# Will this change to a Trainium2 kernel pass its check?

The kernel runs 3 model parts in a row (siglip, confl, internlm) on the 8 cores of one Trainium2 chip. It is written with Tile and Bass and kept as a source tree under src/, which a build step joins into one file. The check builds it, runs it in the instruction-level simulator with the race detector on, and compares the outputs with a reference. The source before the change passes.

## The change

~~~diff
--- /dev/null
+++ b/src/common/gains.py
@@ -0,0 +1,31 @@
+from concourse import mybir
+ALU = mybir.AluOpType
+NORMS = (("siglip_{}_m", 9), ("confl_{}_f1", 8), ("confl_{}_a", 8), ("confl_{}_c", 8), ("confl_{}_f2", 8))
+FIRST = (0, 9, 17, 25, 33)
+M, F1, A, C, F2 = range(5)
+def load(eng, a, s, ins):
+    for (name, k), lo in zip(NORMS, FIRST):
+        for letter, tile in (("g", "gcol"), ("b", "bcol")):
+            eng.dma_start(out=a[tile][:, lo : lo + k], in_=ins[name.format(letter)].rearrange("(p c) -> p c", c=k)).then_inc(s.norm_in, 16)
+def keep(nc, a, s):
+    nc.vector.wait_ge(s.norm_in, 160)
+    nc.vector.tensor_copy(a["gain"][:, :], a["gcol"][:, :])
+    nc.vector.drain()
+def bias(nc, a, s, norm, ps, w, parts, done=True):
+    t, k, lo = nc.tensor, NORMS[norm][1], FIRST[norm]
+    t.wait_ge(s.norm_in, 160)
+    for j, rows in parts:
+        for c in range(k):
+            x = t.matmul(ps[0:rows, j : j + 1], w(c, j), a["bcol"][:, lo + c : lo + c + 1], start=c == 0, stop=c == k - 1, skip_group_check=True)
+    done and x.then_inc(s.nb_pe, 1)
+def add(nc, s, norm, *pairs):
+    nc.vector.wait_ge(s.nb_pe, norm + 1)
+    for cols, ps in pairs:
+        x = nc.vector.tensor_tensor(cols, ps, cols, ALU.add)
+    x.then_inc(s.nb_dve, 1)
+def scale(nc, a, s, norm, out, w):
+    for c in range(NORMS[norm][1]):
+        g = a["gain"][:, FIRST[norm] + c : FIRST[norm] + c + 1]
+        x = nc.vector.tensor_scalar(out(c), w(c), g, None, ALU.mult)
+    x.then_inc(s.ns_dve, 1)
+
--- a/src/common/own.py
+++ b/src/common/own.py
@@ -8,6 +8,8 @@
 DIRECT = ((0, 3, 4), (0, 2, 3, 4, 5))
 HALVED = (2, 5)
 def place(a, h, k, W):
+    if k < 0:
+        return a.f32(h, W)
     return a.f32(BANK + h, W) if k in DIRECT[h] else a["xown"][:, h, 0:W]
 def ones(a, h, k):
     return (a["selh"], a["selgh"]) if k in DIRECT[h] and k in HALVED else (a["sel"], a["selg"])
@@ -55,12 +57,10 @@
     v.wait_ge(s.own_pe[h], 2 * k + 3)
     v.tensor_scalar(tot[:, 2:3], ps[:, 0:1], ps[:, 0:1], ps[:, 1:2], ALU.mult, ALU.subtract)
     return ps[:, 0:1], rsqrt1(v, tot[:, 2:3], a["nw"][:, h, :])
-def normalize(nc, a, s, h, k, W, gain, bias):
-    v, xn, tmp = nc.vector, a[f"xn{h}"][:, 0:W], a[f"tmp{h}"][:, 0:W]
+def normalize(nc, a, s, h, k, W):
     mean, r = moments(nc, a, s, h, k)
-    v.scalar_tensor_tensor(tmp, place(a, h, k, W), mean, gain, ALU.subtract, ALU.mult)
-    v.drain()
-    v.scalar_tensor_tensor(xn, tmp, r, bias, ALU.mult, ALU.add)
+    nc.vector.drain()
+    nc.vector.tensor_scalar(a[f"xn{h}"][:, 0:W], place(a, h, k, W), mean, r, ALU.subtract, ALU.mult)
     turn(nc, a, s, h, W)
 def turn(nc, a, s, h, W):
     v, xn, K = nc.vector, a[f"xn{h}"][:, 0:W], W // 32
--- a/src/common/plan.py
+++ b/src/common/plan.py
@@ -43,7 +43,7 @@
                 ("iP", F, 128, 2, 129), ("iPz", BF, 128, 2, 2, 2, 64), ("idiag", BF, 128, 2, 128), ("iPT", BF, 128, 2, 64, 2, 2), ("mixI", BF, 128, 2, 128), ("y2o", BF, 128, 256),
                 ("rms1", F, 128, 1), ("rms", F, 128, 1), ("rscale", F, 128, 1))
 def weights():
-    yield chain(86272, 94464, ("normS", BF, 128, 2, 288), ("normL", BF, 128, 10, 256))
+    yield chain(86272, 94464, ("normL", BF, 128, 2, 256), ("gcol", BF, 128, 41), ("bcol", BF, 128, 41), ("gain", F, 128, 41))
     yield chain(94880, 128480, ("sw_qkv", BF, 128, 3, 9, 144), ("sw_o", BF, 128, 2, 1152), ("sw_up", BF, 128, 9, 538), ("sw_down", BF, 128, 5, 1152))
     yield chain(94464, 102656, ("v0", BF, 128, 16, 2, 128))
     yield chain(102656, 110848, ("v1", BF, 128, 16, 2, 128))
@@ -54,6 +54,7 @@
     yield chain(144864, 153056, ("iw_o", BF, 128, 16, 256))
     yield chain(175584, SLAB, ("kTc", BF, 128, 128, 128))
     yield chain(191968, 208352, ("rowT", BF, 1, 2048), ("sg_qkv", BF, 128, 3, 9, 144))
+    yield chain(191968, 201664, ("sg_up", BF, 128, 9, 538))
     yield chain(175584, 191968, ("rowC", BF, 1, 4096))
 def tables():
     for part in (constants, owner, exchange, scratch, weights):
--- a/src/common/sems.py
+++ b/src/common/sems.py
@@ -2,8 +2,8 @@
 at_c at_v at_x con_pool con_dve col_act fin fin1 fin2 fin3 pw_in
 vec_in1 vec_in2 vec_in3 qk_pe qk_dve qk_act v_pe
 v_act v_dve res_pe h1_act h1_dve vec_in cst_dve vec_pe vec_dve rot_pe rot_dve
-rot_act tab_pe tab_dve norm_in row_in glu_pe glu_act glu_dve cv_pe cv_dve cv_tr
-cv_act sent sent0 il_rms il_new il_pt norm_in2 y2_pe y2_act kt_pe kt_act il_pe il_dve il_act il_sq fold_dve il_fold
+rot_act tab_pe tab_dve norm_in glu_pe glu_act glu_dve cv_pe cv_dve cv_tr
+cv_act nb_pe nb_dve ns_dve sent sent0 il_rms il_new il_pt norm_in2 y2_pe y2_act kt_pe kt_act il_pe il_dve il_act il_sq fold_dve il_fold
 fold_pe fold_w fold_k hand_pe y_dve""".split()
 HALVES = ["own_pe", "own_dve", "own_act", "res_in"]
 REMOTE = ["gat0", "gat1", "sct00", "sct01", "sct10", "sct11", "conv", "yout0", "yout1", "yout2", "last", "free", "hello", "rms"]
--- a/src/confl/attn.py
+++ b/src/confl/attn.py
@@ -2,7 +2,7 @@
 from src.common.warm import warm
 from src.confl import chain, plan
 from src.confl.config import D, DH, W
-def run(nc, a, s, stream, n, outs, pieces, k0):
+def run(nc, a, s, stream, n, outs, pieces, k0, behind):
     nc.tensor.wait_ge(s.rot_dve, 7)
     rows = lambda hd: slice(64 * hd, 64 * hd + 64)
     q = lambda hd, t: a["qT"][:, hd, t * 128 : t * 128 + 128]
@@ -15,6 +15,7 @@
     fill = lambda: (warm(nc, a, 5, attention.PV[0][0]), nc.tensor.wait_ge(s.rot_act, 4))
     attention.run(nc, a, s, n, q, k, v, mix, lambda hd: 0.0, DH, 64, fill, {0: [rest], 8: half0[0:2], 9: half0[2:4]})
     mlp.down(out(1), {})
+    behind()
     for h in range(2):
         own.seed(nc, a, s, h, k0, W)
     chain.collect(nc, a, s, 0, k0, 1.0, True)
--- a/src/confl/chain.py
+++ b/src/confl/chain.py
@@ -20,13 +20,12 @@
     v.tensor_copy(x[:, 0:W], new)
     v.drain()
     own.rows(nc, a, s, h, x[:, 0:W])
-def norm(a, n):
-    return a["normL"][:, 2 * n, :], a["normL"][:, 2 * n + 1, :]
-def settle(nc, a, s, h, k, n):
+def settle(nc, a, s, h, k):
     own.average(nc, a, s, h, k)
-    own.normalize(nc, a, s, h, k, W, *norm(a, n))
+    own.normalize(nc, a, s, h, k, W)
 def final(nc, a, s, h, k):
-    v, x, tmp, (gain, bias) = nc.vector, own.place(a, h, k, W), a[f"tmp{h}"][:, 0:W], norm(a, 4)
+    v, x, tmp, gain, bias = nc.vector, own.place(a, h, k, W), a[f"tmp{h}"][:, 0:W], a["normL"][:, 0, :], a["normL"][:, 1, :]
+    v.wait_ge(s.norm_in2, 128)
     mean, r = own.moments(nc, a, s, h, k)
     v.scalar_tensor_tensor(tmp, x, mean, gain, own.ALU.subtract, own.ALU.mult)
     v.drain()
--- a/src/confl/conv.py
+++ b/src/confl/conv.py
@@ -1,5 +1,5 @@
 from concourse import mybir
-from src.common import exchange, mlp, tokens
+from src.common import exchange, gains, mlp, tokens
 from src.common.exchange import ARRIVE
 from src.common.rsqrt import rsqrt
 from src.confl import plan
@@ -9,10 +9,17 @@
 AX = mybir.AxisListType
 GLU = ((0, 1), (2, 3))
 CV = (4, 7, 0, 1)
+def fold(nc, a, s, cols):
+    w = a["cw_pw1"]
+    nc.tensor.wait_ge(s.pw_in, 32)
+    gains.bias(nc, a, s, gains.C, a.f32(7, 2), lambda c, i: w[:, i, c, :], [(i, 128) for i in range(2)])
+    gains.add(nc, s, gains.C, (cols, a.f32(7, 2)))
+    gains.scale(nc, a, s, gains.C, lambda c: w[:, :, c, :], lambda c: w[:, :, c, :])
 def glu(nc, a, s, stream, h, arrived, vec):
     t, hall, w = nc.tensor, a[f"hall{h}"], a["cw_pw1"]
     t.wait_ge(s.gat[h], ARRIVE * arrived)
-    t.wait_ge(s.pw_in, 32)
+    t.wait_ge(s.ns_dve, gains.C + 1)
+    nc.scalar.wait_ge(s.nb_dve, gains.C + 1)
     for i in (1, 0):
         for c in range(K):
             x = t.matmul(a.f32(GLU[h][i], 256), w[:, i, c, :], tokens.half(hall, c), start=c == 0, stop=c == K - 1)
--- a/src/confl/ff.py
+++ b/src/confl/ff.py
@@ -1,9 +1,21 @@
 from concourse import mybir
-from src.common import mlp
+from src.common import gains, mlp
 from src.confl.config import D, FF, K
 ACT = mybir.ActivationFunctionType
+def fold(nc, a, s, stream, f, norm, bank, load, cols):
+    w = a[f"cw_{f}up"]
+    tiles = w[:, :, :].rearrange("p c (q m) -> p c m q", m=len(FF))
+    nc.tensor.wait_ge(*stream.at(load))
+    gains.bias(nc, a, s, norm, a.f32(bank, 4), lambda c, m: tiles[:, c, m, :], list(enumerate(FF)))
+    def rest():
+        gains.add(nc, s, norm, (cols, a.f32(bank, 4)))
+        gains.scale(nc, a, s, norm, lambda c: w[:, c, :], lambda c: w[:, c, :])
+    return rest
 def up(nc, a, s, stream, h, f, n, arrived, bias, load, hooks):
     cols = a[f"cw_{f}up"][:, :, :].rearrange("p c (q m) -> p c m q", m=len(FF))
+    norm = {"f1": gains.F1, "f2": gains.F2}[f]
+    nc.tensor.wait_ge(s.ns_dve, norm + 1)
+    nc.scalar.wait_ge(s.nb_dve, norm + 1)
     mlp.up(nc, a, s, h, n, K, lambda c, m: cols[:, c, m, :], FF, ACT.Silu, lambda m: bias[:, m : m + 1], arrived, stream.at(load), hooks)
 def down(nc, a, s, stream, h, f, n, pieces, load, hooks, later=None):
     lhs = lambda m, u: a[f"hid{h}"][:, m, u * 128 : u * 128 + 128]
--- a/src/confl/plan.py
+++ b/src/confl/plan.py
@@ -1,9 +1,9 @@
 from concourse import bass
+from src.common.vectors import spread
 from src.confl.config import TAPS
 (F1UP, F1DOWN, WQ, WK, WV, WO, COS, SIN, B_F1, B_O, PW2, B_PW2, B_F2, F2UP, F2DOWN) = range(20, 35)
 PIDS = 2
 ROW = {"b_f1down": (B_F1, 4), "b_o": (B_O, 5), "b_pw2": (B_PW2, 6), "b_f2down": (B_F2, 7)}
-NORM = ("f1", "a", "c", "f2", "out")
 def vectors(vec, row, ins):
     g = lambda n: ins[f"confl_{n}"]
     for n in ("b_f1up", "b_f2up"):
@@ -37,15 +37,9 @@
     for i in range(2):
         src = rows(ins["confl_w_pw1"], 8)[:, :, bass.ds(pid * 128 + 1024 * i, 128)]
         nc.sync.dma_start(out=a["cw_pw1"][:, i, :, :], in_=src).then_inc(s.pw_in, 16)
-def norm_rows(nc, s, ins, rows):
-    for i, n in enumerate(NORM):
-        for j in range(2):
-            nc.gpsimd.dma_start(out=rows[2 * i + j, :], in_=ins["confl_" + ("g_", "b_")[j] + n]).then_inc(s.row_in, 16)
-def norms(nc, a, s, rows):
-    nc.sync.wait_ge(s.row_in, 160)
-    for g in range(4):
-        src = rows[:, 256 * g : 256 * g + 256].unsqueeze(0).broadcast_to([32, 10, 256])
-        nc.sync.dma_start(out=a["normL"][32 * g : 32 * g + 32, :, :], in_=src).then_inc(s.norm_in2, 16)
+def load_norm(nc, a, s, ins):
+    for i, n in enumerate(("g_out", "b_out")):
+        spread(nc.sync, a["normL"][:, i, :], ins[f"confl_{n}"], s.norm_in2)
 def load_last(eng, a, stream, ins, which):
     name, k = ("f2up", 8) if which == F2UP else ("f2down", 4)
     stream.load(eng, which, a[f"cw_{name}"][:, :, :], rows(ins[f"confl_w_{name}"], k))
--- a/src/confl/qkv.py
+++ b/src/confl/qkv.py
@@ -1,5 +1,5 @@
 from concourse import mybir
-from src.common import mlp, tokens
+from src.common import gains, mlp, tokens
 from src.common.exchange import ARRIVE
 from src.confl import plan
 from src.confl.config import K, SCALE
@@ -8,6 +8,14 @@
 ACC, SWAP, VT = (0, 1, 4), (7, 2), (3, 5)
 ORDER = ((0, 1), (1, 0))
 SWAPPED = (3, 5)
+def fold(nc, a, s, stream, cols):
+    w = a["cw_qkv"]
+    mlp.free(nc, s, 2)
+    for i in range(3):
+        nc.tensor.wait_ge(*stream.at(plan.WQ + i))
+    gains.bias(nc, a, s, gains.A, a.f32(2, 3), lambda c, i: w[:, i, c, :], [(i, 128) for i in range(3)])
+    gains.add(nc, s, gains.A, (cols, a.f32(2, 3)))
+    gains.scale(nc, a, s, gains.A, lambda c: w[:, :, c, :], lambda c: w[:, :, c, :])
 def project(nc, a, s, stream, h, arrived, vec):
     t, v, hall, w = nc.tensor, nc.vector, a[f"hall{h}"], a["cw_qkv"]
     cols = slice(h * 256, h * 256 + 256)
@@ -29,6 +37,8 @@
         mlp.free(nc, s, SWAP[i])
         t.wait_ge(s.rot_dve, 4 * h + (ORDER[h].index(i) + 1))
         t.matmul(a.f32(SWAP[i], 256), a["swap"][:, :], (a["qraw"], a["kraw"])[i][:, cols], start=True, stop=True).then_inc(s.rot_pe, 1)
+    t.wait_ge(s.ns_dve, gains.A + 1)
+    nc.scalar.wait_ge(s.nb_dve, gains.A + 1)
     t.wait_ge(s.gat[h], ARRIVE * arrived)
     first, second = ORDER[h]
     part(first, 1)
--- a/src/confl/tables.py
+++ b/src/confl/tables.py
@@ -32,5 +32,4 @@
 def loaded(nc, s, stream):
     for i, _ in plan.ROW.values():
         nc.tensor.wait_ge(*stream.at(i))
-    nc.vector.wait_ge(s.norm_in2, 64)
 
--- a/src/prologue.py
+++ b/src/prologue.py
@@ -1,10 +1,10 @@
-from src.common import consts, exchange, vectors
+from src.common import consts, exchange, gains, vectors
 from src.common.exchange import ARRIVE
 from src.confl import plan as cplan
 from src.internlm import plan as iplan
 from src.siglip import entry, qkv
 from src.siglip import plan as splan
-def first(nc, a, s, stream, ins, vs, vc, vt, rows):
+def first(nc, a, s, stream, ins, vs, vc, vt):
     pid = nc.scalar.partition_id()
     entry.load(nc, a, s, ins, pid)
     splan.vectors(vs, ins)
@@ -12,7 +12,6 @@
     splan.load(nc, a, stream, ins)
     consts.make(nc, a, s)
     exchange.prepare(nc, s)
-    cplan.norm_rows(nc, s, ins, rows)
     cplan.vectors(vc, vt, ins)
     iplan.vectors(vc, vt, ins)
     cplan.vectors_pid(vc, ins, pid)
@@ -32,10 +31,10 @@
 def small(nc, a, s, stream, ins):
     for eng in (nc.scalar, nc.gpsimd):
         eng.wait_ge(s.gat[1], ARRIVE)
-    splan.load_norm(nc, a, s, ins)
+    gains.load(nc.gpsimd, a, s, ins)
     splan.load_rows(nc, a, stream, ins)
     cplan.load_rows(nc, a, stream, ins)
-def bulk(nc, a, s, stream, ins, rows, pid):
+def bulk(nc, a, s, stream, ins, pid):
     wait = lambda sem, n: nc.sync.wait_ge(sem, ARRIVE * n)
     keys = lambda *r: iplan.keys(nc.sync, a, stream, ins, range(*r))
     values = lambda *r: iplan.values(nc.sync, a, stream, ins, range(*r))
@@ -48,32 +47,33 @@
     wait(s.sct[1][1], 1)
     keys(0, 1)
     wait(s.gat[1], 2)
-    cplan.norms(nc, a, s, rows)
+    keys(1, 2)
     wait(s.sct[0][1], 2)
-    keys(1, 3)
-    values(2, 3)
+    keys(2, 3)
+    cplan.load(nc, a, stream, ins, cplan.WQ)
     wait(s.sct[1][1], 2)
-    cplan.load(nc, a, stream, ins, cplan.WQ)
     keys(3, 5)
     wait(s.sct[0][1], 3)
-    keys(5, 6)
+    keys(5, 7)
     wait(s.gat[1], 4)
     cplan.load_gated(nc, a, s, ins, pid)
     iplan.weights(nc.sync, a, stream, ins)
     values(0, 2)
+    cplan.load_norm(nc, a, s, ins)
     wait(s.sct[1][1], 4)
-    keys(6, 7)
+    keys(7, 8)
     wait(s.gat[1], 5)
     cplan.load_last(nc.sync, a, stream, ins, cplan.F2UP)
+    values(2, 3)
+    wait(s.conv, 1)
+    cplan.load_last(nc.sync, a, stream, ins, cplan.F2DOWN)
+    wait(s.sct[1][1], 5)
+    iplan.last(nc.sync, a, stream, ins)
+    wait(s.gat[0], 6)
     values(3, 4)
-    wait(s.conv, 1)
-    keys(7, 8)
-    wait(s.sct[1][1], 5)
-    cplan.load_last(nc.sync, a, stream, ins, cplan.F2DOWN)
     wait(s.sct[1][1], 6)
     values(4, 5)
     wait(s.gat[1], 7)
-    iplan.last(nc.sync, a, stream, ins)
     values(5, 8)
 def columns(nc, a, s, vs, vt, vc):
     ps = a.f32(7, vs.w)
--- a/src/schedule.py
+++ b/src/schedule.py
@@ -1,6 +1,6 @@
 from concourse import mybir
 from src import prologue
-from src.common import exchange, mlp, outputs, own, plan, vectors
+from src.common import exchange, gains, mlp, outputs, own, plan, vectors
 from src.common.arena import Arena
 from src.common.exchange import ARRIVE
 from src.common.sems import Sems
@@ -23,48 +23,51 @@
     key = lambda c: keys.chunk(nc, a, s, stream, c, (4, 7))
     got = lambda h, k, factor, seeded=False: chain.collect(nc, a, s, h, k, factor, seeded)
     take = lambda h: chain.handover(nc, a, s, h, 1, 288)
-    go = lambda h, k, n: chain.settle(nc, a, s, h, k, n)
+    go = lambda h, k: chain.settle(nc, a, s, h, k)
     out = lambda h, k: own.launch(nc, a, s, h, k, 256)
     keep = lambda h, k: own.save(nc, a, s, h, k, 256)
     sattn.run(nc, a, s, stream)
     table(nc, a, ACT.Gelu_apprx_tanh, 0)
-    warm(nc, a, 5, 4)
     schain.settle(nc, a, s, 0)
+    gains.add(nc, s, gains.M, (S("b_up")[:, 0:4], a.f32(7, 4)), (S("b_up")[0:26, 4:5], a.f32(7, 5)[0:26, 4:5]))
     own.launch(nc, a, s, 0, 0, 288)
     own.save(nc, a, s, 0, 0, 288)
     schain.collect(nc, a, s, 1)
-    warm(nc, a, 4, 4)
+    fold1 = ff.fold(nc, a, s, stream, "f1", gains.F1, 4, cplan.F1UP, C("b_f1up")[:, 0:4])
+    warm(nc, a, 3, 2)
     schain.settle(nc, a, s, 1)
     own.launch(nc, a, s, 1, 0, 288)
     own.save(nc, a, s, 1, 0, 288)
-    warm(nc, a, 7, 4)
-    up_bias = a["vecS"][:, vs.col["b_up"] : vs.col["b_up"] + 4], S("b_up_t")
+    fold1()
+    warm(nc, a, 7, 2)
+    up_bias = S("b_up")[:, 0:5]
     sff.up(nc, a, s, stream, 0, up_bias, {})
     tables.loaded(nc, s, stream)
     tables.expand(nc, a, s, stream, a["taps"])
     cqkv.clear(nc, a, s)
     sff.down(nc, a, s, stream, 0, {})
-    sff.up(nc, a, s, stream, 1, up_bias, {3: lambda: take(0), 4: lambda: go(0, 1, 0)})
+    sff.up(nc, a, s, stream, 1, up_bias, {3: lambda: take(0), 4: lambda: go(0, 1)})
     sff.down(nc, a, s, stream, 1, {1: lambda: out(0, 1)})
     table(nc, a, ACT.Silu, 1)
     tables.turn(nc, a, s)
     warm(nc, a, 3, 4)
     up1 = lambda h, hooks: ff.up(nc, a, s, stream, h, "f1", 10 + 4 * h, 3, C("b_f1up"), cplan.F1UP, hooks)
     down1 = lambda h, hooks: ff.down(nc, a, s, stream, h, "f1", 10 + 4 * h, (24 + 4 * h, 20 + 4 * h, 4), cplan.F1DOWN, hooks)
-    up1(0, {2: lambda: take(1), 3: lambda: go(1, 1, 0)})
+    up1(0, {2: lambda: take(1), 3: lambda: go(1, 1)})
     down1(0, {0: lambda: out(1, 1)})
     nc.tensor.wait_ge(s.tab_dve, 3)
     key(0)
+    cqkv.fold(nc, a, s, stream, C("b_q")[:, 0:3])
     nc.tensor.wait_ge(s.up_act, 14)
-    warm(nc, a, 9, 0)
-    up1(1, {2: lambda: got(0, 2, 0.5), 3: lambda: go(0, 2, 1)})
+    warm(nc, a, 5, 0)
+    up1(1, {2: lambda: got(0, 2, 0.5), 3: lambda: go(0, 2)})
     down1(1, {})
     nc.gpsimd.wait_ge(s.sct[1][1], ARRIVE * 3)
     out(0, 2)
     own.seed(nc, a, s, 1, 2, 256)
     key(1)
     got(1, 2, 0.5, True)
-    go(1, 2, 1)
+    go(1, 2)
     nc.tensor.wait_ge(s.kt_act, 4)
     warm(nc, a, 10, 0)
     cqkv.project(nc, a, s, stream, 0, 4, C1)
@@ -76,14 +79,14 @@
     cqkv.rotate(nc, a, s, 1)
     keep(1, 2)
     outputs.send(nc, s, s.yout0, *((full[0], a[f"y0_{h}"][:, :], h) for h in range(2)))
-    attn.run(nc, a, s, stream, 8, 4, (32, 28, 4), 3)
+    attn.run(nc, a, s, stream, 8, 4, (32, 28, 4), 3, lambda: conv.fold(nc, a, s, C("b_u")[:, 0:2]))
     table(nc, a, ACT.Sigmoid, 3)
-    go(0, 3, 2)
+    go(0, 3)
     out(0, 3)
     key(2)
     keep(0, 3)
     got(1, 3, 1.0, True)
-    go(1, 3, 2)
+    go(1, 3)
     out(1, 3)
     keep(1, 3)
     for b in range(4):
@@ -104,10 +107,11 @@
     conv.norm(nc, a, s, C1)
     for j, h in enumerate((1, 0)):
         conv.project(nc, a, s, stream, h, (40 + 4 * j, 32 + 2 * j, 8 + 2 * j), {})
+    ff.fold(nc, a, s, stream, "f2", gains.F2, 2, cplan.F2UP, C("b_f2up")[:, 0:4])()
     nc.tensor.wait_ge(s.cv_dve, 4)
     for h in (1, 0):
         got(h, 4, 1.0, True)
-        go(h, 4, 3)
+        go(h, 4)
         out(h, 4)
         for c in (5, 6) if h else ():
             key(c)
@@ -158,13 +162,12 @@
     vs, vc, vt = vectors.Vectors(), vectors.Vectors(), vectors.Vectors()
     rows = (outs[0], outs[1][0:256, :], outs[1][256:512, :])
     full = [nc.dram_tensor(f"full{i}", list(o.shape), BF) for i, o in enumerate(rows)]
-    norms = nc.dram_tensor("norms", [10, 1024], BF)
-    done = {(s.fin, 1): [full[0][:, :]], (s.fin1, 1): [full[2][:, :]], (s.fin3, 1): [full[1][:, :]], (s.fin2, 1): a.listed(None, range(8)) + [norms[:, :]]}
+    done = {(s.fin, 1): [full[0][:, :]], (s.fin1, 1): [full[2][:, :]], (s.fin3, 1): [full[1][:, :]], (s.fin2, 1): a.listed(None, range(8))}
     with tc.tile_critical(name="layers", done=done):
-        pid = prologue.first(nc, a, s, stream, ins, vs, vc, vt, norms[:, :])
+        pid = prologue.first(nc, a, s, stream, ins, vs, vc, vt)
         start.run(nc, a, s, stream, a["vecS"][:, vs.col["b_q"] :], lambda: prologue.first_columns(nc, a, s, vs), lambda: prologue.columns(nc, a, s, vs, vt, vc),
                   lambda: prologue.small(nc, a, s, stream, ins))
-        prologue.bulk(nc, a, s, stream, ins, norms[:, :], pid)
+        prologue.bulk(nc, a, s, stream, ins, pid)
         blocks(nc, a, s, stream, vs, vc, full)
         tail(nc, a, s, full)
         mix.values(nc, a, s, stream)
--- a/src/siglip/attn.py
+++ b/src/siglip/attn.py
@@ -1,5 +1,5 @@
-from src.common import attention, mlp
-from src.siglip import chain, plan, qkv
+from src.common import attention, gains, mlp
+from src.siglip import chain, ff, plan, qkv
 from src.siglip.config import D, DH
 def run(nc, a, s, stream):
     q = lambda hd, t: a["qT"][:, hd, t * 128 : t * 128 + 128]
@@ -24,7 +24,11 @@
     attention.run(nc, a, s, 0, q, k, v, mix, lambda hd: a["qkvb"][0:DH, 4 + hd : 5 + hd], DH, 0, fill, {0: [values], 1: [rest], 8: half0[0:3], 9: half0[3:6]})
     mlp.down(project(nc, a, s, stream, 1), {})
     chain.loaded(nc, s, stream)
-    chain.collect(nc, a, s, 0)
+    gains.keep(nc, a, s)
+    nc.vector.wait_ge(*stream.at(plan.UP))
+    gains.scale(nc, a, s, gains.M, lambda c: a["sg_up"][:, c, :], lambda c: a["sw_up"][:, c, :])
+    chain.collect(nc, a, s, 0, lambda: ff.fold(nc, a, s, stream, (0, 1), False))
+    ff.fold(nc, a, s, stream, (2, 3, 4), True)
 def project(nc, a, s, stream, h):
     lhs = lambda m, u: a["mixT"][:, m, h * 256 + u * 128 : h * 256 + u * 128 + 128]
     ready = [(s.at_x, 2 * h + 1), (s.at_x, 2 * h + 2)]
--- a/src/siglip/chain.py
+++ b/src/siglip/chain.py
@@ -4,12 +4,12 @@
 def loaded(nc, s, stream):
     for load in (plan.BO, plan.BD):
         nc.tensor.wait_ge(*stream.at(load))
-    nc.vector.wait_ge(s.norm_in, 128)
-def collect(nc, a, s, h):
+def collect(nc, a, s, h, before=lambda: None):
     own.seed(nc, a, s, h, 0, W)
+    before()
     own.total(nc, a, s, h, 0, W)
     own.update(nc, a, s, h, 0, W)
 def settle(nc, a, s, h):
     own.average(nc, a, s, h, 0)
-    own.normalize(nc, a, s, h, 0, W, a["normS"][:, 0, :], a["normS"][:, 1, :])
+    own.normalize(nc, a, s, h, 0, W)
 
--- a/src/siglip/entry.py
+++ b/src/siglip/entry.py
@@ -1,7 +1,6 @@
-from concourse import bass, mybir
+from concourse import bass
 from src.common import own
 from src.siglip.config import W
-ALU = mybir.AluOpType
 def load(nc, a, s, ins, pid):
     for t in range(4):
         src = ins["siglip_x"][bass.ds(pid * 16 + 128 * t, 16), :]
@@ -16,11 +15,7 @@
     nc.vector.wait_ge(s.res_pe, h + 1)
     own.rows(nc, a, s, h, a.f32(h, W))
 def settle(nc, a, s, h):
-    v = nc.vector
-    mean, r = own.moments(nc, a, s, h, -1)
-    v.drain()
-    v.tensor_scalar(a[f"xn{h}"][:, :], a.f32(h, W), mean, r, ALU.subtract, ALU.mult)
-    own.turn(nc, a, s, h, W)
+    own.normalize(nc, a, s, h, -1, W)
 def residual(nc, a):
     for h in range(2):
         nc.vector.tensor_copy(a["xown"][:, h, 0:W], a.f32(h, W))
--- a/src/siglip/ff.py
+++ b/src/siglip/ff.py
@@ -1,12 +1,19 @@
 from concourse import mybir
-from src.common import mlp
+from src.common import gains, mlp
 from src.siglip import plan
 from src.siglip.config import D, FF, K
 ACT = mybir.ActivationFunctionType
+def columns(w):
+    cols = w[:, :, 0:512].rearrange("p c (q m) -> p c m q", m=4)
+    return lambda c, m: cols[:, c, m, :] if m < 4 else w[:, c, 512:538]
+def fold(nc, a, s, stream, parts, done):
+    nc.tensor.wait_ge(*stream.at(plan.UP))
+    gains.bias(nc, a, s, gains.M, a.f32(7, 5), columns(a["sw_up"]), [(m, FF[m]) for m in parts], done)
 def up(nc, a, s, stream, h, bias, hooks):
-    cols = a["sw_up"][:, :, 0:512].rearrange("p c (q m) -> p c m q", m=4)
-    w = lambda c, m: cols[:, c, m, :] if m < 4 else a["sw_up"][:, c, 512:538]
-    mlp.up(nc, a, s, h, 5 * h, K, w, FF, ACT.Gelu_apprx_tanh, lambda m: bias[0][:, m : m + 1] if m < 4 else bias[1][:, 0:1], 2, stream.at(plan.UP), hooks)
+    w = columns(a["sg_up"])
+    nc.tensor.wait_ge(s.ns_dve, 1)
+    nc.scalar.wait_ge(s.nb_dve, 1)
+    mlp.up(nc, a, s, h, 5 * h, K, w, FF, ACT.Gelu_apprx_tanh, lambda m: bias[:, m : m + 1], 2, stream.at(plan.UP), hooks)
 def down(nc, a, s, stream, h, hooks):
     lhs = lambda m, u: a[f"hid{h}"][0 : FF[m], m, u * 128 : u * 128 + 128]
     ready = [(s.up_act, 5 * h + m + 1) for m in range(5)]
--- a/src/siglip/plan.py
+++ b/src/siglip/plan.py
@@ -1,4 +1,3 @@
-from src.common.vectors import spread
 from src.siglip.config import DH
 WQ, WK, WV, BO, BD, UP, DOWN, DOWN_T, WO = range(9)
 FIRST = 2
@@ -19,9 +18,6 @@
 def load_rows(nc, a, stream, ins):
     for i, n in ((BO, "b_o"), (BD, "b_down")):
         stream.load(nc.scalar, i, a["brow"][:, i - BO, :], ins[f"siglip_{n}"].rearrange("(g w) -> g w", g=4))
-def load_norm(nc, a, s, ins):
-    for i, n in enumerate(("g_m", "b_m")):
-        spread(nc.gpsimd, a["normS"][:, i, :], ins[f"siglip_{n}"], s.norm_in)
 def load_rest(nc, a, s, stream, ins):
     g = lambda n: ins[f"siglip_{n}"]
     put = lambda i, out, in_: stream.load(nc.sync, i, out, in_)
~~~

## Review

The change places gcol, bcol, gain and sg_up in the weight slab, folds norm gains into weights, and reorders the bulk loads. Which tiles in src/common/plan.py lie on bytes 86272 to 94464 and 191968 to 201664, and how are chains of tiles placed there?

~~~text
$ cat -n src/common/plan.py | sed -n '1,75p'
1	from concourse import mybir
2	BF, F = mybir.dt.bfloat16, mybir.dt.float32
3	SLAB = 208896
4	def chain(o, end, *items):
5	    out = {}
6	    for name, dtype, *shape in items:
7	        n = 4 if dtype == F else 2
8	        for s in shape[1:]:
9	            n *= s
10	        out[name] = (o, shape, dtype)
11	        o += -(-n // 32) * 32
12	    assert o <= end, (items[0][0], o, end)
13	    return out
14	def constants():
15	    yield chain(0, 2176, ("ident", BF, 128, 128), ("sel", BF, 128, 2, 32), ("gsum", F, 128, 128), ("selg", BF, 4, 128),
16	                ("perm", BF, 128, 128), ("fold", F, 128, 32), ("ident32", F, 128, 128), ("junk", F, 128, 8), ("ones", F, 128, 1), ("parity", F, 128, 2))
17	    yield chain(208352, 208896, ("ones1", F, 1, 128), ("eps", F, 1, 2, 2))
18	    yield chain(2176, 11072, ("biasA", BF, 128, 9), ("gainA", F, 128, 9), ("vecS", F, 128, 64),
19	                ("vecC", F, 128, 64), ("taps", F, 128, 17), ("brow", BF, 4, 8, 288), ("qkvb", F, 128, 6))
20	def owner():
21	    both = lambda name, dtype, n: ((name + "0", dtype, 128, n), (name + "1", dtype, 128, n))
22	    yield chain(11072, 22528, ("xown", F, 128, 2, 288), *both("xn", BF, 288), *both("tmp", F, 288),
23	                *both("hsend", BF, 288), ("st", F, 128, 2, 6), ("mv", F, 128, 2, 2), ("tot", F, 128, 2, 4), ("nw", F, 128, 2, 8),
24	                *both("y0_", BF, 288), *both("y1_", BF, 256), ("y2", BF, 128, 256),
25	                ("selh", BF, 128, 2, 32), ("selgh", BF, 4, 128))
26	def exchange():
27	    both = lambda name, *shape: ((name + "0", BF, *shape), (name + "1", BF, *shape))
28	    yield chain(22528, 55296, *both("hall", 128, 8, 288), *both("part", 128, 2, 1152), *both("recv", 128, 2, 1152), *both("hid", 128, 5, 256))
29	    yield chain(50176, 55296, ("y2all", BF, 128, 8, 256))
30	    yield chain(31744, 40960, ("h1", BF, 128, 9, 512))
31	    yield chain(50176, 55296, ("x64", BF, 64, 1152))
32	def scratch():
33	    yield chain(55296, 67776, ("qT", BF, 128, 2, 512), ("kT", BF, 128, 2, 512), ("V", BF, 128, 4, 144), ("P", BF, 128, 3, 512),
34	                ("PT", BF, 128, 2, 512), ("mixT", BF, 128, 2, 512), ("sm", F, 128, 4, 4))
35	    yield chain(55296, 67776, ("rowS", BF, 1, 5632))
36	    yield chain(67776, 86272, ("cs", BF, 128, 2, 4, 32), ("cexp", BF, 128, 8, 128), ("cosT", BF, 128, 512), ("sinT", BF, 128, 512),
37	                ("swap", BF, 128, 128), ("diag", BF, 128, 15, 128), ("uT", BF, 128, 526), ("qraw", BF, 128, 512), ("kraw", BF, 128, 512),
38	                ("vraw", BF, 128, 2, 256), ("rt", F, 128, 2, 256), ("sig", F, 128, 2, 256), ("cst", F, 128, 4, 6), ("cmv", F, 128, 4, 2),
39	                ("csq", F, 128, 2, 4), ("ctot", F, 128, 2, 4), ("cstall", F, 128, 8, 8), ("cn", BF, 128, 4, 128))
40	    yield chain(68288, 70336, ("inverse", BF, 128, 3, 128))
41	    yield chain(67776, 86272, ("it1", F, 128, 256), ("it2", F, 128, 128), ("rot", F, 128, 128), ("prod", F, 128, 256), ("vT", BF, 128, 128),
42	                ("vN", BF, 128, 128), ("qI", BF, 128, 128, 2), ("sT", F, 128, 256), ("im", F, 128, 6), ("isum", F, 128, 10),
43	                ("iP", F, 128, 2, 129), ("iPz", BF, 128, 2, 2, 2, 64), ("idiag", BF, 128, 2, 128), ("iPT", BF, 128, 2, 64, 2, 2), ("mixI", BF, 128, 2, 128), ("y2o", BF, 128, 256),
44	                ("rms1", F, 128, 1), ("rms", F, 128, 1), ("rscale", F, 128, 1))
45	def weights():
46	    yield chain(86272, 94464, ("normS", BF, 128, 2, 288), ("normL", BF, 128, 10, 256))
47	    yield chain(94880, 128480, ("sw_qkv", BF, 128, 3, 9, 144), ("sw_o", BF, 128, 2, 1152), ("sw_up", BF, 128, 9, 538), ("sw_down", BF, 128, 5, 1152))
48	    yield chain(94464, 102656, ("v0", BF, 128, 16, 2, 128))
49	    yield chain(102656, 110848, ("v1", BF, 128, 16, 2, 128))
50	    yield chain(112096, 128480, ("v2", BF, 128, 16, 2, 128), ("v3", BF, 128, 16, 2, 128))
51	    yield chain(128480, 175584, ("cw_f1up", BF, 128, 8, 512), ("cw_f1down", BF, 128, 4, 1024), ("cw_qkv", BF, 128, 3, 8, 128), ("cw_o", BF, 128, 1, 1024),
52	                ("cw_pw1", BF, 128, 2, 8, 128), ("cw_pw2", BF, 128, 1, 1024), ("cw_f2up", BF, 128, 8, 512), ("cw_f2down", BF, 128, 4, 1024))
53	    yield chain(128480, 144864, ("iw_q", BF, 128, 16, 256), ("iw_k", BF, 128, 16, 128), ("iw_v", BF, 128, 16, 128))
54	    yield chain(144864, 153056, ("iw_o", BF, 128, 16, 256))
55	    yield chain(175584, SLAB, ("kTc", BF, 128, 128, 128))
56	    yield chain(191968, 208352, ("rowT", BF, 1, 2048), ("sg_qkv", BF, 128, 3, 9, 144))
57	    yield chain(175584, 191968, ("rowC", BF, 1, 4096))
58	def tables():
59	    for part in (constants, owner, exchange, scratch, weights):
60	        yield from part()
~~~

The diff places sg_up at 191968 inside kTc (175584 to 208352), over bytes of rowT and sg_qkv; 41 columns sit in gcol, bcol and gain. Hazards: key chunks loaded over sg_up, rowT or sg_qkv still read, PSUM banks 7 and 2, semaphore counts, load queue order. In which order does src/prologue.py issue rows, key loads and value loads?

~~~text
$ cat -n src/prologue.py | sed -n '1,80p'
1	from src.common import consts, exchange, vectors
2	from src.common.exchange import ARRIVE
3	from src.confl import plan as cplan
4	from src.internlm import plan as iplan
5	from src.siglip import entry, qkv
6	from src.siglip import plan as splan
7	def first(nc, a, s, stream, ins, vs, vc, vt, rows):
8	    pid = nc.scalar.partition_id()
9	    entry.load(nc, a, s, ins, pid)
10	    splan.vectors(vs, ins)
11	    vectors.load(nc.sync, vs, a["rowS"], s.vec_in, slice(splan.FIRST))
12	    splan.load(nc, a, stream, ins)
13	    consts.make(nc, a, s)
14	    exchange.prepare(nc, s)
15	    cplan.norm_rows(nc, s, ins, rows)
16	    cplan.vectors(vc, vt, ins)
17	    iplan.vectors(vc, vt, ins)
18	    cplan.vectors_pid(vc, ins, pid)
19	    vectors.load(nc.sync, vs, a["rowS"], s.vec_in1, slice(splan.FIRST, None))
20	    vectors.load(nc.sync, vt, a["rowT"], s.vec_in3)
21	    vectors.load(nc.sync, vc, a["rowC"], s.vec_in2, slice(-cplan.PIDS))
22	    vectors.load(nc.scalar, vc, a["rowC"], s.vec_in2, slice(-cplan.PIDS, None))
23	    here = nc.sync.partition_id()
24	    nc.tensor.wait_ge(s.con_dve, 1)
25	    return here
26	def first_columns(nc, a, s, vs):
27	    ps = a.f32(7, vs.w)
28	    vectors.columns(nc, a, vs, a["rowS"], ps, (s.vec_in, 16 * splan.FIRST), s.vec_pe, slice(0, 18))
29	    nc.scalar.wait_ge(s.vec_pe, 1)
30	    nc.scalar.copy(a["biasA"][:, :], ps[:, 0:9])
31	    nc.scalar.copy(a["gainA"][:, :], ps[:, 9:18]).then_inc(s.col_act, 1)
32	def small(nc, a, s, stream, ins):
33	    for eng in (nc.scalar, nc.gpsimd):
34	        eng.wait_ge(s.gat[1], ARRIVE)
35	    splan.load_norm(nc, a, s, ins)
36	    splan.load_rows(nc, a, stream, ins)
37	    cplan.load_rows(nc, a, stream, ins)
38	def bulk(nc, a, s, stream, ins, rows, pid):
39	    wait = lambda sem, n: nc.sync.wait_ge(sem, ARRIVE * n)
40	    keys = lambda *r: iplan.keys(nc.sync, a, stream, ins, range(*r))
41	    values = lambda *r: iplan.values(nc.sync, a, stream, ins, range(*r))
42	    wait(s.gat[1], 1)
43	    splan.load_rest(nc, a, s, stream, ins)
44	    cplan.load_first(nc, a, stream, ins)
45	    cplan.load(nc, a, stream, ins, cplan.WO)
46	    cplan.load(nc, a, stream, ins, cplan.PW2)
47	    nc.sync.wait_ge(s.vec_pe, 4)
48	    wait(s.sct[1][1], 1)
49	    keys(0, 1)
50	    wait(s.gat[1], 2)
51	    cplan.norms(nc, a, s, rows)
52	    wait(s.sct[0][1], 2)
53	    keys(1, 3)
54	    values(2, 3)
55	    wait(s.sct[1][1], 2)
56	    cplan.load(nc, a, stream, ins, cplan.WQ)
57	    keys(3, 5)
58	    wait(s.sct[0][1], 3)
59	    keys(5, 6)
60	    wait(s.gat[1], 4)
61	    cplan.load_gated(nc, a, s, ins, pid)
62	    iplan.weights(nc.sync, a, stream, ins)
63	    values(0, 2)
64	    wait(s.sct[1][1], 4)
65	    keys(6, 7)
66	    wait(s.gat[1], 5)
67	    cplan.load_last(nc.sync, a, stream, ins, cplan.F2UP)
68	    values(3, 4)
69	    wait(s.conv, 1)
70	    keys(7, 8)
71	    wait(s.sct[1][1], 5)
72	    cplan.load_last(nc.sync, a, stream, ins, cplan.F2DOWN)
73	    wait(s.sct[1][1], 6)
74	    values(4, 5)
75	    wait(s.gat[1], 7)
76	    iplan.last(nc.sync, a, stream, ins)
77	    values(5, 8)
78	def columns(nc, a, s, vs, vt, vc):
79	    ps = a.f32(7, vs.w)
80	    nc.tensor.wait_ge(s.col_act, 1)
~~~

src/prologue.py lines 42 to 77 put every bulk load on the sync queue; key chunk 1 now waits for gat[1] and chunk 2 for sct[0][1], both before chunks 4, 5 and 6, which share bytes with sg_up. The fold of f1 leaves sums in bank 4 and that of siglip in bank 7. Which banks does src/common/mlp.py write, and which waits free them?

~~~text
$ cat -n src/common/mlp.py | sed -n '1,70p'
1	from concourse import mybir
2	from src.common import exchange, tokens
3	from src.common.exchange import ARRIVE
4	ACT = mybir.ActivationFunctionType
5	def up(nc, a, s, h, n, K, w, sizes, func, bias, arrived, loaded, hooks):
6	    t, hall, hid = nc.tensor, a[f"hall{h}"], a[f"hid{h}"]
7	    t.wait_ge(s.gat[h], ARRIVE * arrived)
8	    t.wait_ge(*loaded)
9	    for m, rows in enumerate(sizes):
10	        ps = a.f32((n + m) % 2, 256)
11	        free(nc, s, (n + m) % 2)
12	        if n + m > 1:
13	            t.wait_ge(s.up_act, n + m - 1)
14	        for c in range(K):
15	            i = t.matmul(ps[0:rows, :], w(c, m), tokens.half(hall, c), start=c == 0, stop=c == K - 1)
16	        i.then_inc(s.up_pe, 1)
17	        nc.scalar.wait_ge(s.up_pe, n + m + 1)
18	        nc.scalar.activation(hid[0:rows, m, :], ps[0:rows, :], func, bias=bias(m)[0:rows, 0:1]).then_inc(s.up_act, 1)
19	        hooks.get(m, lambda: None)()
20	def pieces(D):
21	    return [(u, lo, min(512, D - lo)) for u in range(2) for lo in range(0, D, 512)]
22	def free(nc, s, bank):
23	    if bank in s.pieces:
24	        nc.tensor.wait_ge(*s.pieces.pop(bank))
25	def steps(nc, a, s, h, n, D, lhs, sizes, w, ready, loaded, dve=(), later=None, banks=(2, 3)):
26	    t, part, count = nc.tensor, a[f"part{h}"], len(pieces(D)) // 2
27	    def copied(q):
28	        mine = sum(p in dve for p in range(q))
29	        return n[1] + q - mine, n[2] + mine
30	    def step(q, u, lo, cols):
31	        if q == 0:
32	            t.wait_ge(*loaded)
33	        bank = banks[(n[0] + q) % len(banks)]
34	        free(nc, s, bank)
35	        ps, on_dve = a.f32(bank, cols), q in dve
36	        s.pieces[bank] = (s.dn_dve, copied(q + 1)[1]) if on_dve else (s.dn_act, copied(q + 1)[0])
37	        for m, rows in enumerate(sizes):
38	            if q == 0 or (u == 1 and lo == 0):
39	                t.wait_ge(*ready[m] if q == 0 else ready[-1])
40	            i = t.matmul(ps, lhs(m, u), w[0:rows, m, lo : lo + cols], start=m == 0, stop=m == len(sizes) - 1)
41	        i.then_inc(s.dn_pe, 1)
42	        eng = nc.vector if on_dve else nc.scalar
43	        eng.wait_ge(s.dn_pe, n[0] + q + 1)
44	        out = part[:, u, lo : lo + cols]
45	        (eng.tensor_copy(out, ps) if on_dve else eng.copy(out, ps)).then_inc(s.dn_dve if on_dve else s.dn_act, 1)
46	        if q % count == count - 1:
47	            send = lambda: scatter(nc, a, s, h, u, D, copied(q + 1))
48	            send() if later is None else later.append(send)
49	    return [lambda q=q, p=p: step(q, *p) for q, p in enumerate(pieces(D))]
50	def down(todo, hooks):
51	    for q, step in enumerate(todo):
52	        step()
53	        hooks.get(q, lambda: None)()
54	def scatter(nc, a, s, h, u, D, copies):
55	    nc.gpsimd.wait_ge(s.dn_act, copies[0])
56	    nc.gpsimd.wait_ge(s.dn_dve, copies[1])
57	    exchange.scatter(nc, s, a[f"recv{h}"][:, u : u + 1, 0:D], a[f"part{h}"][:, u : u + 1, 0:D], s.sct[h][u])
~~~

In which order does src/schedule.py place the keys and the halves, and what do S and C return?

~~~text
$ cat -n src/schedule.py | sed -n '14,93p'
14	from src.siglip import attn as sattn
15	from src.siglip import chain as schain
16	from src.siglip import ff as sff
17	from src.siglip import start
18	ACT = mybir.ActivationFunctionType
19	BF = mybir.dt.bfloat16
20	def blocks(nc, a, s, stream, vs, vc, full):
21	    S, C = (lambda n: a["vecS"][:, vs.col[n] :]), (lambda n: a["vecC"][:, vc.col[n] :])
22	    C1 = lambda n: C(n)[:, 0:1]
23	    key = lambda c: keys.chunk(nc, a, s, stream, c, (4, 7))
24	    got = lambda h, k, factor, seeded=False: chain.collect(nc, a, s, h, k, factor, seeded)
25	    take = lambda h: chain.handover(nc, a, s, h, 1, 288)
26	    go = lambda h, k, n: chain.settle(nc, a, s, h, k, n)
27	    out = lambda h, k: own.launch(nc, a, s, h, k, 256)
28	    keep = lambda h, k: own.save(nc, a, s, h, k, 256)
29	    sattn.run(nc, a, s, stream)
30	    table(nc, a, ACT.Gelu_apprx_tanh, 0)
31	    warm(nc, a, 5, 4)
32	    schain.settle(nc, a, s, 0)
33	    own.launch(nc, a, s, 0, 0, 288)
34	    own.save(nc, a, s, 0, 0, 288)
35	    schain.collect(nc, a, s, 1)
36	    warm(nc, a, 4, 4)
37	    schain.settle(nc, a, s, 1)
38	    own.launch(nc, a, s, 1, 0, 288)
39	    own.save(nc, a, s, 1, 0, 288)
40	    warm(nc, a, 7, 4)
41	    up_bias = a["vecS"][:, vs.col["b_up"] : vs.col["b_up"] + 4], S("b_up_t")
42	    sff.up(nc, a, s, stream, 0, up_bias, {})
43	    tables.loaded(nc, s, stream)
44	    tables.expand(nc, a, s, stream, a["taps"])
45	    cqkv.clear(nc, a, s)
46	    sff.down(nc, a, s, stream, 0, {})
47	    sff.up(nc, a, s, stream, 1, up_bias, {3: lambda: take(0), 4: lambda: go(0, 1, 0)})
48	    sff.down(nc, a, s, stream, 1, {1: lambda: out(0, 1)})
49	    table(nc, a, ACT.Silu, 1)
50	    tables.turn(nc, a, s)
51	    warm(nc, a, 3, 4)
52	    up1 = lambda h, hooks: ff.up(nc, a, s, stream, h, "f1", 10 + 4 * h, 3, C("b_f1up"), cplan.F1UP, hooks)
53	    down1 = lambda h, hooks: ff.down(nc, a, s, stream, h, "f1", 10 + 4 * h, (24 + 4 * h, 20 + 4 * h, 4), cplan.F1DOWN, hooks)
54	    up1(0, {2: lambda: take(1), 3: lambda: go(1, 1, 0)})
55	    down1(0, {0: lambda: out(1, 1)})
56	    nc.tensor.wait_ge(s.tab_dve, 3)
57	    key(0)
58	    nc.tensor.wait_ge(s.up_act, 14)
59	    warm(nc, a, 9, 0)
60	    up1(1, {2: lambda: got(0, 2, 0.5), 3: lambda: go(0, 2, 1)})
61	    down1(1, {})
62	    nc.gpsimd.wait_ge(s.sct[1][1], ARRIVE * 3)
63	    out(0, 2)
64	    own.seed(nc, a, s, 1, 2, 256)
65	    key(1)
66	    got(1, 2, 0.5, True)
67	    go(1, 2, 1)
68	    nc.tensor.wait_ge(s.kt_act, 4)
69	    warm(nc, a, 10, 0)
70	    cqkv.project(nc, a, s, stream, 0, 4, C1)
71	    out(1, 2)
72	    cqkv.rotate(nc, a, s, 0)
73	    warm(nc, a, 4, 5)
74	    cqkv.project(nc, a, s, stream, 1, 4, C1)
75	    table(nc, a, ACT.Exp, 2)
76	    cqkv.rotate(nc, a, s, 1)
77	    keep(1, 2)
78	    outputs.send(nc, s, s.yout0, *((full[0], a[f"y0_{h}"][:, :], h) for h in range(2)))
79	    attn.run(nc, a, s, stream, 8, 4, (32, 28, 4), 3)
80	    table(nc, a, ACT.Sigmoid, 3)
81	    go(0, 3, 2)
82	    out(0, 3)
83	    key(2)
84	    keep(0, 3)
85	    got(1, 3, 1.0, True)
86	    go(1, 3, 2)
87	    out(1, 3)
88	    keep(1, 3)
89	    for b in range(4):
90	        mlp.free(nc, s, b)
91	    warm(nc, a, 5, 2)
92	    conv.glu(nc, a, s, stream, 0, 5, C1)
93	    warm(nc, a, 4, 2)
~~~

src/common/mlp.py line 10 takes banks 0 and 1 and line 33 by default banks 2 and 3, with free popping the wait of lines 22 to 24; S and C in src/schedule.py line 21 return slices from the named column onward. Which banks do rows, average, turn and total of src/common/own.py write, and does bank 7 or 4 lie among them?

~~~text
$ cat -n src/common/own.py | sed -n '1,80p'
1	from concourse import mybir
2	from src.common import exchange
3	from src.common.exchange import ARRIVE
4	from src.common.rsqrt import rsqrt1
5	ALU = mybir.AluOpType
6	BANK = 5
7	BIAS = (0, 1, 4, 5, 6, 7)
8	DIRECT = ((0, 3, 4), (0, 2, 3, 4, 5))
9	HALVED = (2, 5)
10	def place(a, h, k, W):
11	    return a.f32(BANK + h, W) if k in DIRECT[h] else a["xown"][:, h, 0:W]
12	def ones(a, h, k):
13	    return (a["selh"], a["selgh"]) if k in DIRECT[h] and k in HALVED else (a["sel"], a["selg"])
14	def stat(a, h):
15	    return a.bank[BANK + h][:, 500:502]
16	def epsilon(nc, a, h, k, first):
17	    return nc.tensor.matmul(stat(a, h), a["ones1"][:, :], a["eps"][:, int(k > 0), :], start=first, stop=False, skip_group_check=True)
18	def seed(nc, a, s, h, k, W):
19	    t, ps, direct = nc.tensor, a.f32(BANK + h, W), k in DIRECT[h]
20	    t.wait_ge(s.own_dve[h], 2 * k + 2)
21	    t.wait_ge(s.own_act[h], sum(j < k for j in DIRECT[h]))
22	    if direct:
23	        t.matmul(ps, a["ident32"][:, :], a["xown"][:, h, 0:W], start=True, stop=False, skip_group_check=True)
24	    epsilon(nc, a, h, k, not direct)
25	    t.matmul(ps, ones(a, h, k)[1][:, :], a["brow"][:, BIAS[k], 0:W], start=False, stop=False, skip_group_check=True)
26	def total(nc, a, s, h, k, W):
27	    t, ps, recv, sel = nc.tensor, a.f32(BANK + h, W), a[f"recv{h}"], ones(a, h, k)[0]
28	    for u in range(2):
29	        t.wait_ge(s.sct[h][u], ARRIVE * (k + 1))
30	        for g in range(4):
31	            i = t.matmul(ps[32 * g : 32 * g + 32, :], sel[:, u, :], recv[:, u, g * W : g * W + W], start=False, stop=u == 1, skip_group_check=True)
32	    i.then_inc(s.own_pe[h], 1)
33	def add(nc, a, s, h, k, W, factor):
34	    v, x = nc.vector, a["xown"][:, h, 0:W]
35	    v.drain()
36	    v.wait_ge(s.own_pe[h], 2 * k + 2)
37	    if k not in DIRECT[h]:
38	        v.scalar_tensor_tensor(x, a.f32(BANK + h, W), factor, x, ALU.mult, ALU.add)
39	        v.drain()
40	def update(nc, a, s, h, k, W, factor=1.0):
41	    add(nc, a, s, h, k, W, factor)
42	    rows(nc, a, s, h, place(a, h, k, W))
43	def rows(nc, a, s, h, x):
44	    v, st, mv = nc.vector, a["st"][:, h, :], a["mv"][:, h, :]
45	    v.bn_stats(st, x)
46	    v.drain()
47	    v.bn_aggr(mv, st)
48	    v.drain()
49	    v.scalar_tensor_tensor(mv[:, 1:2], mv[:, 0:1], mv[:, 0:1], mv[:, 1:2], ALU.mult, ALU.add).then_inc(s.own_dve[h], 1)
50	def average(nc, a, s, h, k):
51	    nc.tensor.wait_ge(s.own_dve[h], 2 * k + 3)
52	    nc.tensor.matmul(stat(a, h), a["gsum"][:, :], a["mv"][:, h, :], start=False, stop=True, skip_group_check=True).then_inc(s.own_pe[h], 1)
53	def moments(nc, a, s, h, k):
54	    v, ps, tot = nc.vector, stat(a, h), a["tot"][:, h, :]
55	    v.wait_ge(s.own_pe[h], 2 * k + 3)
56	    v.tensor_scalar(tot[:, 2:3], ps[:, 0:1], ps[:, 0:1], ps[:, 1:2], ALU.mult, ALU.subtract)
57	    return ps[:, 0:1], rsqrt1(v, tot[:, 2:3], a["nw"][:, h, :])
58	def normalize(nc, a, s, h, k, W, gain, bias):
59	    v, xn, tmp = nc.vector, a[f"xn{h}"][:, 0:W], a[f"tmp{h}"][:, 0:W]
60	    mean, r = moments(nc, a, s, h, k)
61	    v.scalar_tensor_tensor(tmp, place(a, h, k, W), mean, gain, ALU.subtract, ALU.mult)
62	    v.drain()
63	    v.scalar_tensor_tensor(xn, tmp, r, bias, ALU.mult, ALU.add)
64	    turn(nc, a, s, h, W)
65	def turn(nc, a, s, h, W):
66	    v, xn, K = nc.vector, a[f"xn{h}"][:, 0:W], W // 32
67	    v.drain()
68	    v.transpose(a[f"hsend{h}"][:, 0:W].rearrange("p (c t) -> p c t", c=K), xn.rearrange("p (q c) -> p c q", c=K)).then_inc(s.own_dve[h], 1)
69	def save(nc, a, s, h, k, W):
70	    nc.scalar.wait_ge(s.own_dve[h], 2 * k + 4)
71	    nc.scalar.copy(a["xown"][:, h, 0:W], place(a, h, k, W)).then_inc(s.own_act[h], 1)
72	def launch(nc, a, s, h, k, W, hold=True):
73	    nc.gpsimd.wait_ge(s.own_dve[h], 2 * k + 4)
74	    exchange.gather(nc, s, a[f"hall{h}"][:, :, 0:W], a[f"hsend{h}"][:, 0:W], s.gat[h])
75	    if hold:
76	        exchange.sent(nc, s)
~~~

src/common/own.py lines 6 and 11 keep its sums in banks 5 and 6, so banks 7 and 4 are untouched there; lines 66 to 68 show features as partition times K plus column, with K = W // 32, the order in which gains.load lays out its k columns. In src/confl/qkv.py, how do the banks of project, its biases and SCALE treat a weight sum added to b_q, and does clear touch bank 2?

~~~text
$ cat -n src/confl/qkv.py | sed -n '1,75p'
1	from concourse import mybir
2	from src.common import mlp, tokens
3	from src.common.exchange import ARRIVE
4	from src.confl import plan
5	from src.confl.config import K, SCALE
6	ALU = mybir.AluOpType
7	ACT = mybir.ActivationFunctionType
8	ACC, SWAP, VT = (0, 1, 4), (7, 2), (3, 5)
9	ORDER = ((0, 1), (1, 0))
10	SWAPPED = (3, 5)
11	def project(nc, a, s, stream, h, arrived, vec):
12	    t, v, hall, w = nc.tensor, nc.vector, a[f"hall{h}"], a["cw_qkv"]
13	    cols = slice(h * 256, h * 256 + 256)
14	    def part(i, n):
15	        t.wait_ge(*stream.at(plan.WQ + i))
16	        if h:
17	            t.wait_ge(*((s.rot_dve, 1), (s.rot_dve, 2), (s.rot_act, 1))[i])
18	        for c in range(K):
19	            x = t.matmul(a.f32(ACC[i], 256), w[:, i, c, :], tokens.half(hall, c), start=c == 0, stop=c == K - 1)
20	        x.then_inc(s.rot_pe, 1)
21	        if i < 2:
22	            v.wait_ge(s.rot_pe, 6 * h + n)
23	            raw = a["qraw"] if i == 0 else a["kraw"]
24	            v.tensor_scalar(raw[:, cols], a.f32(ACC[i], 256), vec("b_k" if i else "b_q"), 1.0 if i else SCALE, ALU.add, ALU.mult).then_inc(s.rot_dve, 1)
25	        else:
26	            nc.scalar.wait_ge(s.rot_pe, 6 * h + n)
27	            nc.scalar.activation(a["vraw"][:, h, :], a.f32(ACC[2], 256), ACT.Identity, bias=vec("b_v")).then_inc(s.rot_act, 1)
28	    def swap(i):
29	        mlp.free(nc, s, SWAP[i])
30	        t.wait_ge(s.rot_dve, 4 * h + (ORDER[h].index(i) + 1))
31	        t.matmul(a.f32(SWAP[i], 256), a["swap"][:, :], (a["qraw"], a["kraw"])[i][:, cols], start=True, stop=True).then_inc(s.rot_pe, 1)
32	    t.wait_ge(s.gat[h], ARRIVE * arrived)
33	    first, second = ORDER[h]
34	    part(first, 1)
35	    part(second, 2)
36	    swap(first)
37	    part(2, 4)
38	    swap(second)
39	    mlp.free(nc, s, VT[h])
40	    t.wait_ge(s.rot_act, 2 * h + 1)
41	    for u in range(2):
42	        x = t.transpose(a.b16(VT[h], 256)[:, u * 128 : u * 128 + 128], a["vraw"][:, h, u * 128 : u * 128 + 128], a["ident"][:, :])
43	    x.then_inc(s.rot_pe, 1)
44	def clear(nc, a, s):
45	    nc.vector.wait_ge(s.at_s, 8)
46	    nc.vector.memset(a["qT"][64:128, 0, :], 0.0)
47	    nc.vector.memset(a["qT"][0:64, 1, :], 0.0)
48	def rotate(nc, a, s, h):
49	    v, cols = nc.vector, slice(h * 256, h * 256 + 256)
50	    for n, i in enumerate(ORDER[h]):
51	        raw, dst = ((a["qraw"], a["qT"]), (a["kraw"], a["kT"]))[i]
52	        t1 = a["rt"][:, i, :]
53	        v.wait_ge(s.rot_pe, 6 * h + SWAPPED[n])
54	        v.tensor_tensor(t1, a.f32(SWAP[i], 256), a["sinT"][:, cols], ALU.mult)
55	        v.tensor_tensor(raw[:, cols], raw[:, cols], a["cosT"][:, cols], ALU.mult)
56	        v.drain()
57	        if i:
58	            v.tensor_tensor(dst[:, 0, cols], raw[:, cols], t1, ALU.add).then_inc(s.rot_dve, 1)
59	        else:
60	            v.tensor_tensor(dst[0:64, 0, cols], raw[0:64, cols], t1[0:64, :], ALU.add)
61	            v.tensor_tensor(dst[64:128, 1, cols], raw[64:128, cols], t1[64:128, :], ALU.add).then_inc(s.rot_dve, 1)
62	    nc.scalar.wait_ge(s.rot_pe, 6 * h + 6)
63	    nc.scalar.copy(a["V"][:, 2 * h : 2 * h + 2, 0:128], a.b16(VT[h], 256).rearrange("p (u e) -> p u e", u=2)).then_inc(s.rot_act, 1)
~~~

In src/confl/qkv.py line 24 adds b_q before SCALE, so an unscaled sum fits; swap and VT use banks 7, 2, 3 and 5, and clear touches no bank. Open: who fills vecS and vecC, is that ordered before an add on the vector engine, and do b_up and b_up_t, b_q, b_k and b_v, b_u and its gate stand in adjacent columns?

~~~text
$ grep -rnE 'vecS"|vecC"|vec_pe|vec_dve|col_act|"b_(up|up_t|q|k|v|u|g|f1up|f2up)"|b_pw1|vec\.add|\.col\[|self\.w|b_f2up' src
src/prologue.py:28:    vectors.columns(nc, a, vs, a["rowS"], ps, (s.vec_in, 16 * splan.FIRST), s.vec_pe, slice(0, 18))
src/prologue.py:29:    nc.scalar.wait_ge(s.vec_pe, 1)
src/prologue.py:31:    nc.scalar.copy(a["gainA"][:, :], ps[:, 9:18]).then_inc(s.col_act, 1)
src/prologue.py:47:    nc.sync.wait_ge(s.vec_pe, 4)
src/prologue.py:80:    nc.tensor.wait_ge(s.col_act, 1)
src/prologue.py:81:    vectors.columns(nc, a, vs, a["rowS"], ps, (s.vec_in1, 16 * (len(vs.loads) - splan.FIRST)), s.vec_pe, slice(18, None))
src/prologue.py:82:    vectors.keep(nc, ps, a["vecS"][:, 0 : vs.w], (s.vec_pe, 2), s.vec_dve)
src/prologue.py:83:    for i, (vec, row, sem, out) in enumerate(((vt, "rowT", s.vec_in3, "taps"), (vc, "rowC", s.vec_in2, "vecC"))):
src/prologue.py:85:        vectors.columns(nc, a, vec, a[row], ps, (sem, 16 * len(vec.loads)), s.vec_pe)
src/prologue.py:86:        vectors.keep(nc, ps, a[out][:, 0 : vec.w], (s.vec_pe, 3 + i), s.vec_dve)
src/prologue.py:88:        eng.wait_ge(s.vec_dve, 3)
src/schedule.py:21:    S, C = (lambda n: a["vecS"][:, vs.col[n] :]), (lambda n: a["vecC"][:, vc.col[n] :])
src/schedule.py:41:    up_bias = a["vecS"][:, vs.col["b_up"] : vs.col["b_up"] + 4], S("b_up_t")
src/schedule.py:52:    up1 = lambda h, hooks: ff.up(nc, a, s, stream, h, "f1", 10 + 4 * h, 3, C("b_f1up"), cplan.F1UP, hooks)
src/schedule.py:116:    up2 = lambda j, h, hooks: ff.up(nc, a, s, stream, h, "f2", 18 + 4 * j, 6, C("b_f2up"), cplan.F2UP, hooks)
src/schedule.py:165:        start.run(nc, a, s, stream, a["vecS"][:, vs.col["b_q"] :], lambda: prologue.first_columns(nc, a, s, vs), lambda: prologue.columns(nc, a, s, vs, vt, vc),
src/internlm/plan.py:8:        vec.add(f"ilm_g{t}", ins["internlm_g_a"][1024 * t : 1024 * t + 1024], 8)
src/common/split.py:6:confl_b_dw confl_b_f2up""".split()
src/common/plan.py:18:    yield chain(2176, 11072, ("biasA", BF, 128, 9), ("gainA", F, 128, 9), ("vecS", F, 128, 64),
src/common/plan.py:19:                ("vecC", F, 128, 64), ("taps", F, 128, 17), ("brow", BF, 4, 8, 288), ("qkvb", F, 128, 6))
src/common/vectors.py:3:        self.n, self.w, self.col, self.loads, self.cuts = 0, 0, {}, [], []
src/common/vectors.py:6:        self.col[name] = self.w
src/common/vectors.py:11:                self.cuts += [(self.w, self.n + b * m + c, m // k, k, p) for p in starts]
src/common/vectors.py:12:                self.w += 1
src/common/sems.py:2:at_c at_v at_x con_pool con_dve col_act fin fin1 fin2 fin3 pw_in
src/common/sems.py:4:v_act v_dve res_pe h1_act h1_dve vec_in cst_dve vec_pe vec_dve rot_pe rot_dve
src/confl/plan.py:9:    for n in ("b_f1up", "b_f2up"):
src/confl/plan.py:10:        vec.add(n, g(n), 4)
src/confl/plan.py:11:    for n in ("b_q", "b_k", "b_v", "g_dw", "b_dw"):
src/confl/plan.py:12:        vec.add(n, g(n))
src/confl/plan.py:15:    for i, n in enumerate(("b_u", "b_gate")):
src/confl/plan.py:16:        vec.add(n, ins["confl_b_pw1"][bass.ds(pid * 128 + 1024 * i, 128)])
src/confl/conv.py:24:    nc.vector.scalar_tensor_tensor(a["uT"][:, 7 + 256 * h : 263 + 256 * h], a.f32(GLU[h][0], 256), vec("b_u"), a["sig"][:, h, :], ALU.add, ALU.mult).then_inc(s.glu_dve, 1)
src/confl/qkv.py:24:            v.tensor_scalar(raw[:, cols], a.f32(ACC[i], 256), vec("b_k" if i else "b_q"), 1.0 if i else SCALE, ALU.add, ALU.mult).then_inc(s.rot_dve, 1)
src/confl/qkv.py:27:            nc.scalar.activation(a["vraw"][:, h, :], a.f32(ACC[2], 256), ACT.Identity, bias=vec("b_v")).then_inc(s.rot_act, 1)
src/siglip/plan.py:8:        vec.add(n, g(n), 9)
src/siglip/plan.py:9:    for n in ("b_q", "b_k", "b_v"):
src/siglip/plan.py:10:        vec.add(n, g(n), 1, 2)
src/siglip/plan.py:11:    vec.add("b_up", g("b_up")[0:512], 4)
src/siglip/plan.py:12:    vec.add("b_up_t", g("b_up")[512:538])
(43 lines in all)
~~~

What do the load and at lines of the stream class, of src/internlm/plan.py and of src/common/exchange.py say on ARRIVE and on the tiles that last and keys fill?

~~~text
$ grep -rnE 'class Stream|def (load|at|keys|values|last|weights|gather|scatter|arrive|load_rest|load_first|load_gated)\b|self\.(sems|count|n|where|sem|at_|pos)|ARRIVE =|iw_o|kTc|stream\.load\(|remote|pieces =' src
src/internlm/mix.py:17:def scatter(nc, a, s):
src/internlm/mix.py:20:def values(nc, a, s, stream):
src/internlm/mix.py:40:def gather(nc, a, s):
src/internlm/mix.py:52:        x = t.matmul(ps, a["hall0"][:, r, g * 128 : g * 128 + 128], a["iw_o"][:, k, :], start=False, stop=k == 15, skip_group_check=True)
src/internlm/spread.py:17:    nc.gpsimd.remote_dma_broadcast_einops(a["rms"][:, :], a["rms1"][16:32, :], remote_sem=s.rms, local_sem=s.sent, repeat="R i f -> S (R i) f")
src/internlm/plan.py:11:def keys(eng, a, stream, ins, chunks):
src/internlm/plan.py:14:        stream.load(eng, KEY[c], a["kTc"][:, KB * c : KB * c + KB, :].rearrange("p b e -> p (b e)"), src[c, :, :])
src/internlm/plan.py:15:def values(eng, a, stream, ins, chunks):
src/internlm/plan.py:21:            stream.load(eng, VAL[c] + 100 * (1 - z), out, src[z])
src/internlm/plan.py:22:def weights(eng, a, stream, ins):
src/internlm/plan.py:26:            stream.load(eng, W[2 * i + t], a[f"iw_{n}"][:, 8 * t : 8 * t + 8, :], src)
src/internlm/plan.py:27:def last(eng, a, stream, ins):
src/internlm/plan.py:28:    stream.load(eng, WO, a["iw_o"][:, :, :], ins["internlm_w_o"].rearrange("(k p) n -> p k n", p=128))
src/internlm/scores.py:21:        x = t.matmul(out[:, b, :], a["kTc"][:, b, :], a["qI"][:, b, :], start=b == 0, stop=b == B - 1, skip_group_check=True)
src/internlm/keys.py:5:    t, out = nc.tensor, a["kTc"][:, plan.KB * c : plan.KB * c + plan.KB, :]
src/common/outputs.py:14:            nc.gpsimd.remote_dma(out, src, remote_sem=sem, local_sem=s.sent0, pid=to.pnc, routing_id=to.rid, dma_engine_mask=ENGINES)
src/common/outputs.py:21:        nc.gpsimd.remote_dma(every[:, rank, :], src, remote_sem=sem, local_sem=s.sent0, pid=to.pnc, routing_id=to.rid, dma_engine_mask=ENGINES)
src/common/arena.py:8:        self.nc = nc
src/common/arena.py:10:        self.base, self.nbytes = nc.lookup_mloc(slab).addr, nbytes
src/common/arena.py:16:            assert offset % 32 == 0 and offset + need <= self.nbytes, (name, offset, need)
src/common/arena.py:18:            self.t[name] = self.nc.alloc_sbuf_tensor_at(name, shape, dtype, offset=self.base + offset)
src/common/stream.py:2:class Stream:
src/common/stream.py:5:    def at(self, key):
src/common/stream.py:8:    def load(self, eng, key, out, in_):
src/common/mlp.py:54:def scatter(nc, a, s, h, u, D, copies):
src/common/plan.py:45:def weights():
src/common/plan.py:54:    yield chain(144864, 153056, ("iw_o", BF, 128, 16, 256))
src/common/plan.py:55:    yield chain(175584, SLAB, ("kTc", BF, 128, 128, 128))
src/common/vectors.py:3:        self.n, self.w, self.col, self.loads, self.cuts = 0, 0, {}, [], []
src/common/vectors.py:7:        self.loads.append((self.n, n, ap))
src/common/vectors.py:11:                self.cuts += [(self.w, self.n + b * m + c, m // k, k, p) for p in starts]
src/common/vectors.py:13:        self.n += n
src/common/vectors.py:14:def load(eng, vec, row, sem, part=slice(None)):
src/common/exchange.py:1:ARRIVE = 16
src/common/exchange.py:2:def gather(nc, s, out, src, sem):
src/common/exchange.py:4:    return nc.gpsimd.remote_dma_broadcast_einops(out, src, remote_sem=sem, local_sem=s.sent, repeat="R p f -> S p R f")
src/common/exchange.py:5:def scatter(nc, s, out, src, sem):
src/common/exchange.py:7:    return nc.gpsimd.remote_dma_broadcast_einops(out, src, remote_sem=sem, local_sem=s.sent, rearrange="R (S i) u f -> S (R i) u f")
src/common/exchange.py:10:    nc.gpsimd.remote_sem_update_broadcast(s.hello, s.sent, release=[])
src/common/sems.py:19:        self.pieces = {}
(69 lines in all)
~~~

Columns b_up and b_up_t, b_q to b_v, and b_u and b_gate are added in neighbouring order, and vectors.keep signals vec_dve; the grep gave only signatures of Stream. New hazard: the f2 fold writes bank 2 with no mlp.free after conv.project. Which banks does conv.project in src/confl/conv.py use, and on which engines are they copied?

~~~text
$ cat -n src/confl/conv.py | sed -n '10,85p'
10	GLU = ((0, 1), (2, 3))
11	CV = (4, 7, 0, 1)
12	def glu(nc, a, s, stream, h, arrived, vec):
13	    t, hall, w = nc.tensor, a[f"hall{h}"], a["cw_pw1"]
14	    t.wait_ge(s.gat[h], ARRIVE * arrived)
15	    t.wait_ge(s.pw_in, 32)
16	    for i in (1, 0):
17	        for c in range(K):
18	            x = t.matmul(a.f32(GLU[h][i], 256), w[:, i, c, :], tokens.half(hall, c), start=c == 0, stop=c == K - 1)
19	        x.then_inc(s.glu_pe, 1)
20	    nc.scalar.wait_ge(s.glu_pe, 2 * h + 1)
21	    nc.scalar.activation(a["sig"][:, h, :], a.f32(GLU[h][1], 256), ACT.Sigmoid, bias=vec("b_gate")).then_inc(s.glu_act, 1)
22	    nc.vector.wait_ge(s.glu_act, h + 1)
23	    nc.vector.wait_ge(s.glu_pe, 2 * h + 2)
24	    nc.vector.scalar_tensor_tensor(a["uT"][:, 7 + 256 * h : 263 + 256 * h], a.f32(GLU[h][0], 256), vec("b_u"), a["sig"][:, h, :], ALU.add, ALU.mult).then_inc(s.glu_dve, 1)
25	def taps(nc, a, s):
26	    p, v = nc.tensor, nc.vector
27	    for t in range(4):
28	        p.wait_ge(s.glu_dve, 2 if t else 1)
29	        for j in range(TAPS):
30	            x = p.matmul(a.f32(CV[t], 128), a["uT"][:, t * 128 + j : t * 128 + j + 128], a["diag"][:, j, :], start=j == 0, stop=j == TAPS - 1)
31	        x.then_inc(s.cv_pe, 1)
32	        v.wait_ge(s.cv_pe, t + 1)
33	        v.bn_stats(a["cst"][:, t, :], a.f32(CV[t], 128))
34	        v.drain()
35	        v.bn_aggr(a["cmv"][:, t, :], a["cst"][:, t, :])
36	    mv, sq = a["cmv"], a["csq"][:, 0, :]
37	    v.drain()
38	    v.tensor_tensor(sq, mv[:, :, 0], mv[:, :, 0], ALU.mult)
39	    v.drain()
40	    v.tensor_tensor(mv[:, :, 1], mv[:, :, 1], sq, ALU.add).then_inc(s.cst_dve, 1)
41	    nc.gpsimd.wait_ge(s.cst_dve, 1)
42	    exchange.gather(nc, s, a["cstall"][:, :, :], mv[:, :, :].rearrange("p t z -> p (t z)"), s.conv)
43	def norm(nc, a, s, vec):
44	    v, tot, sq = nc.vector, a["ctot"], a["csq"][:, 0, :]
45	    v.wait_ge(s.conv, ARRIVE)
46	    v.tensor_reduce(tot[:, :, :], a["cstall"][:, :, :].rearrange("p r (t z) -> p z t r", z=2), AX.X, ALU.add)
47	    v.drain()
48	    v.tensor_scalar(tot[:, :, :], tot[:, :, :], 0.125, None, ALU.mult)
49	    v.drain()
50	    v.tensor_tensor(sq, tot[:, 0, :], tot[:, 0, :], ALU.mult)
51	    v.drain()
52	    v.scalar_tensor_tensor(tot[:, 1, :], sq, EPS, tot[:, 1, :], ALU.subtract, ALU.subtract)
53	    rs = rsqrt(v, tot[:, 1, :], a["csq"])
54	    v.drain()
55	    for n, t in enumerate((2, 3, 0, 1)):
56	        h = t // 2
57	        v.tensor_scalar(a["cn"][:, t, :], a.f32(CV[t], 128), tot[:, 0, t : t + 1], rs[:, t : t + 1], ALU.subtract, ALU.mult).then_inc(s.cv_dve, 1)
58	        nc.tensor.wait_ge(s.cv_dve, n + 1)
59	        nc.tensor.transpose(a.b16(2 + h, 256)[:, (t % 2) * 128 : (t % 2) * 128 + 128], a["cn"][:, t, :], a["ident"][:, :]).then_inc(s.cv_tr, 1)
60	        if t % 2:
61	            nc.scalar.wait_ge(s.cv_tr, n + 1)
62	            nc.scalar.activation(a["mixT"][:, 0, h * 256 : h * 256 + 256], a.b16(2 + h, 256), ACT.Silu, bias=vec("b_dw"), scale=vec("g_dw")).then_inc(s.cv_act, 1)
63	def project(nc, a, s, stream, h, pieces, hooks):
64	    lhs = lambda m, u: a["mixT"][:, 0, h * 256 + u * 128 : h * 256 + u * 128 + 128]
65	    mlp.down(mlp.steps(nc, a, s, h, pieces, D, lhs, [128], a["cw_pw2"], [(s.cv_act, 2 - h)], stream.at(plan.PW2), (1, 3), banks=CV), hooks)
~~~

conv.project uses banks 4, 7, 0 and 1 (line 65), and its h = 0 half waits cv_act 2, after the line 62 read of bank 2, so the f2 fold has bank 2 clear. Open: the siglip fold and conv.fold write bank 7 after attention, f1 writes bank 4. Which banks does src/common/attention.py use, and who reads them?

~~~text
$ cat -n src/common/attention.py | sed -n '1,75p'
1	from concourse import mybir
2	ALU = mybir.AluOpType
3	ACT = mybir.ActivationFunctionType
4	AX = mybir.AxisListType
5	COMBOS = 8
6	SCORES = (0, 1, 3)
7	PV = ((2, 2), (4, 7))
8	def score(nc, a, s, n, i, q, k):
9	    if n + i > 2:
10	        nc.tensor.wait_ge(s.at_e, n + i - 2)
11	    nc.tensor.matmul(a.f32(SCORES[i % 3]), q(i % 2, i // 2), k(i % 2), start=True, stop=True).then_inc(s.at_s, 1)
12	def peak(nc, a, s, n, i):
13	    nc.vector.wait_ge(s.at_s, n + i + 1)
14	    nc.vector.tensor_reduce(a["sm"][:, i % 4, 0:1], a.f32(SCORES[i % 3]), AX.X, ALU.max, negate=True).then_inc(s.at_m, 1)
15	def power(nc, a, s, n, i):
16	    sm = a["sm"][:, i % 4, :]
17	    nc.scalar.wait_ge(s.at_m, n + i + 1)
18	    if n + i > 2:
19	        nc.scalar.wait_ge(s.at_t, n + i - 2)
20	    nc.scalar.activation(a["P"][:, i % 3, :], a.f32(SCORES[i % 3]), ACT.Exp, bias=sm[:, 0:1], accum_out=sm[:, 1:2]).then_inc(s.at_e, 1)
21	def scale(nc, a, s, n, i):
22	    sm, last = a["sm"][:, i % 4, :], i == COMBOS - 1
23	    nc.vector.wait_ge(s.at_e, n + i + 1)
24	    nc.vector.reciprocal(sm[:, 2:3], sm[:, 1:2]).then_inc(s.at_r, 1)
25	    eng = nc.vector if last else nc.gpsimd
26	    if last:
27	        eng.drain()
28	        eng.wait_ge(s.at_p, n + i)
29	    else:
30	        eng.wait_ge(s.at_r, n + i + 1)
31	    if n + i > 2:
32	        eng.wait_ge(s.at_t, n + i - 2)
33	    eng.tensor_scalar(a["inverse"][:, i % 3, :], a["ident"][:, :], sm[:, 2:3], None, ALU.mult).then_inc(s.at_p, 1)
34	def turn(nc, a, s, n, i):
35	    t, P, ps = nc.tensor, a["P"][:, i % 3, :], a.f32(5 + i % 2)
36	    t.wait_ge(s.at_p, n + i + 1)
37	    if n + i > 1:
38	        t.wait_ge(s.at_c, n + i - 1)
39	    for c in range(4):
40	        x = t.matmul(ps[:, c * 128 : c * 128 + 128], P[:, c * 128 : c * 128 + 128], a["inverse"][:, i % 3, :], start=True, stop=True, skip_group_check=True)
41	    x.then_inc(s.at_t, 1)
42	def keep(nc, a, s, n, i):
43	    nc.scalar.wait_ge(s.at_t, n + i + 1)
44	    if n + i > 1:
45	        nc.scalar.wait_ge(s.at_v, n + i - 1)
46	    nc.scalar.copy(a["PT"][:, i % 2, :], a.f32(5 + i % 2)).then_inc(s.at_c, 1)
47	def region(a, i, dh, rows):
48	    lo, col = rows * (i % 2), 0 if rows or i // 4 else 256 * (i % 2)
49	    return a.bank[PV[i // 4][i % 2]][lo : lo + dh, col : col + 256]
50	def weigh(nc, a, s, n, i, v, dh, rows):
51	    nc.tensor.wait_ge(s.at_c, n + i + 1)
52	    c0 = (i // 2 % 2) * 128
53	    po = region(a, i, dh, rows)[:, c0 : c0 + 128]
54	    for c in range(4):
55	        x = nc.tensor.matmul(po, v(c, i % 2), a["PT"][:, i % 2, c * 128 : c * 128 + 128], start=c == 0, stop=c == 3, skip_group_check=True)
56	    x.then_inc(s.at_v, 1)
57	def out(nc, a, s, n, i, mix, bias, dh, rows):
58	    nc.vector.wait_ge(s.at_v, n + max(i, 3) + 1)
59	    nc.vector.tensor_scalar(mix(i % 2, i // 4), region(a, i, dh, rows), bias(i % 2), None, ALU.add).then_inc(s.at_x, 1)
60	def run(nc, a, s, n, q, k, v, mix, bias, dh, rows, fill, between):
61	    score(nc, a, s, n, 0, q, k)
62	    peak(nc, a, s, n, 0)
63	    power(nc, a, s, n, 0)
64	    for i in (1, 2):
65	        score(nc, a, s, n, i, q, k)
66	        peak(nc, a, s, n, i)
67	    for i in range(COMBOS + 2):
68	        if i + 1 < COMBOS:
69	            power(nc, a, s, n, i + 1)
70	        if i < COMBOS:
71	            scale(nc, a, s, n, i)
72	        if i == 0:
73	            fill()
74	        if i == 6:
75	            for j in (2, 3):
~~~

In src/common/attention.py line 7 puts the second half of the outputs in banks 4 and 7, read by the vector engine at line 59 with at_x, which siglip project(1) awaits by the ready list of the diff. Open: which other banks do the mlp.steps calls of attention and feed-forward, tables, keys and warm use?

~~~text
$ grep -rnE 'mlp\.steps\(|[^_]banks=|b16\([0-9BK(]|def warm|a\.f32\((bank|[0-9])|class Stream|def spread|chunk\(nc|for g in range\(4\)|self\.(s|last|total|done|queues)\[|s\.pieces\[|ready = ' src
src/prologue.py:27:    ps = a.f32(7, vs.w)
src/prologue.py:79:    ps = a.f32(7, vs.w)
src/schedule.py:23:    key = lambda c: keys.chunk(nc, a, s, stream, c, (4, 7))
src/schedule.py:100:        keys.chunk(nc, a, s, stream, c, (2, 3))
src/internlm/mix.py:11:    nc.tensor.matmul(a.f32(2, 256), a["perm"][:, :], a["y1_1"][:, :], start=True, stop=True).then_inc(s.y2_pe, 1)
src/internlm/mix.py:13:    nc.scalar.copy(a["y2"][:, :], a.f32(2, 256)).then_inc(s.y2_act, 1)
src/internlm/mix.py:14:    s.pieces[2] = (s.y2_act, 1)
src/internlm/mix.py:26:        ps, mine = a.f32(bank, 2 * n), slice(half * n, half * n + n)
src/internlm/scores.py:10:    t, ps = nc.tensor, a.f32(2, 256)
src/internlm/scores.py:26:    t.transpose(a.b16(6, B), a["vT"][:, :], a["ident"][:, :]).then_inc(s.il_pe, 1)
src/internlm/scores.py:28:    nc.scalar.copy(a["vN"][:, :], a.b16(6, B)).then_inc(s.il_act, 1)
src/internlm/scores.py:38:    return a.f32(3, 258).rearrange("p (g s) -> p g s", g=2)
src/internlm/qkv.py:34:    nc.scalar.copy(a["vT"][:, :], a.f32(7, B)).then_inc(s.il_act, 1)
src/internlm/qkv.py:48:    turn(nc, a, by_group(a.f32(0, 2 * B)), by_group(a["it1"][:, :]), q).then_inc(s.il_dve, 1)
src/internlm/qkv.py:50:    turn(nc, a, a.f32(1, B), a["it2"][:, 0:B], a["rot"][:, :])
src/internlm/keys.py:4:def chunk(nc, a, s, stream, c, banks):
src/common/warm.py:1:def warm(nc, a, n, bank):
src/common/warm.py:4:        nc.tensor.matmul(a.f32(bank), a["ident"][:, :], zeros, start=True, stop=True, skip_group_check=True)
src/common/stream.py:2:class Stream:
src/common/mlp.py:25:def steps(nc, a, s, h, n, D, lhs, sizes, w, ready, loaded, dve=(), later=None, banks=(2, 3)):
src/common/mlp.py:35:        ps, on_dve = a.f32(bank, cols), q in dve
src/common/mlp.py:36:        s.pieces[bank] = (s.dn_dve, copied(q + 1)[1]) if on_dve else (s.dn_act, copied(q + 1)[0])
src/common/vectors.py:28:def spread(eng, out, ap, sem):
src/common/vectors.py:30:    for g in range(4):
src/common/own.py:30:        for g in range(4):
src/common/attention.py:35:    t, P, ps = nc.tensor, a["P"][:, i % 3, :], a.f32(5 + i % 2)
src/common/attention.py:46:    nc.scalar.copy(a["PT"][:, i % 2, :], a.f32(5 + i % 2)).then_inc(s.at_c, 1)
src/confl/ff.py:10:    ready = [(s.up_act, n + m + 1) for m in range(len(FF))]
src/confl/ff.py:11:    mlp.down(mlp.steps(nc, a, s, h, pieces, D, lhs, FF, a[f"cw_{f}down"], ready, stream.at(load), (), later), hooks)
src/confl/chain.py:9:    v, t, x, y, ps, new = nc.vector, nc.tensor, a["xown"][:, h, :], a[f"y0_{h}"], a.f32(own.BANK + h, Ws), a.f32(7, W)
src/confl/tables.py:26:        x = t.transpose(a.b16(7)[:, n * 128 : n * 128 + 128], a["cexp"][:, n, :], a["ident"][:, :])
src/confl/tables.py:30:        x = v.tensor_copy(dst[:, :].rearrange("e (p t) -> e t p", t=4), a.b16(7)[:, 512 * i : 512 * i + 512].rearrange("e (t p) -> e t p", t=4))
src/confl/attn.py:23:    return mlp.steps(nc, a, s, h, pieces, D, lhs, [128], a["cw_o"], [(s.at_x, outs + 2 * h + 2)], stream.at(plan.WO), (1, 3), banks=(2, 3, 0, 1))
src/confl/plan.py:46:    for g in range(4):
src/confl/conv.py:59:        nc.tensor.transpose(a.b16(2 + h, 256)[:, (t % 2) * 128 : (t % 2) * 128 + 128], a["cn"][:, t, :], a["ident"][:, :]).then_inc(s.cv_tr, 1)
src/confl/conv.py:62:            nc.scalar.activation(a["mixT"][:, 0, h * 256 : h * 256 + 256], a.b16(2 + h, 256), ACT.Silu, bias=vec("b_dw"), scale=vec("g_dw")).then_inc(s.cv_act, 1)
src/confl/conv.py:65:    mlp.down(mlp.steps(nc, a, s, h, pieces, D, lhs, [128], a["cw_pw2"], [(s.cv_act, 2 - h)], stream.at(plan.PW2), (1, 3), banks=CV), hooks)
src/siglip/ff.py:12:    ready = [(s.up_act, 5 * h + m + 1) for m in range(5)]
src/siglip/ff.py:14:    mlp.down(mlp.steps(nc, a, s, h, (12 + 6 * h, 8 + 6 * h, 4), D, lhs, FF, a["sw_down"], ready, stream.at(plan.DOWN)), hooks)
src/siglip/attn.py:30:    ready = [(s.at_x, 2 * h + 1), (s.at_x, 2 * h + 2)]
(42 lines in all)
~~~

src/confl/attn.py line 23 uses banks 2, 3, 0 and 1, src/confl/ff.py line 11 and src/siglip/ff.py line 14 the default 2 and 3, and tables and chain bank 7; the siglip projection is not among the lines shown, and of Stream only the class line is. Which banks does the siglip projection use, and which semaphore and count does Stream hand out?

~~~text
$ grep -rnE '\[key\]|[( ]key\b[],)]|semaphore\(|mlp\.steps\(nc, a, s, h, .*(D, lhs)|[^_]banks|FF = |def at|return self|sem\w*\[|self\.at\b|self\.sems' src
src/internlm/keys.py:4:def chunk(nc, a, s, stream, c, banks):
src/internlm/keys.py:9:        ps, n = a.b16(banks[i]), 2 * c + i
src/internlm/keys.py:10:        mlp.free(nc, s, banks[i])
src/internlm/keys.py:19:        src = a.b16(banks[i]).rearrange("p (r b q) -> p b q r", r=GROUP, b=plan.KB)
src/common/arena.py:19:    def listed(self, names, banks, without=()):
src/common/arena.py:21:        return [self.t[n][(slice(None),) * len(self.t[n].shape)] for n in names] + [self.bank[b][:, :] for b in banks]
src/common/arena.py:23:        return self.t[name]
src/common/arena.py:25:        return self.bank[i][:, 0:n]
src/common/arena.py:27:        return self.bank[i][:, :].bitcast(BF16)[:, 0:n]
src/common/stream.py:4:        self.ring, self.place = [tc.alloc_semaphore(f"load{i}") for i in range(RING)], {}
src/common/stream.py:5:    def at(self, key):
src/common/stream.py:6:        i = self.place[key]
src/common/stream.py:7:        return self.ring[i % RING], 16 * (i // RING + 1)
src/common/stream.py:8:    def load(self, eng, key, out, in_):
src/common/stream.py:10:        i = self.place[key] = len(self.place)
src/common/mlp.py:25:def steps(nc, a, s, h, n, D, lhs, sizes, w, ready, loaded, dve=(), later=None, banks=(2, 3)):
src/common/mlp.py:33:        bank = banks[(n[0] + q) % len(banks)]
src/common/sems.py:13:            setattr(self, n, tc.alloc_semaphore(n))
src/common/sems.py:15:            setattr(self, n, [tc.alloc_semaphore(f"{n}{h}") for h in range(2)])
src/common/sems.py:17:            setattr(self, n, tc.alloc_semaphore(n, fresh=True))
src/confl/ff.py:11:    mlp.down(mlp.steps(nc, a, s, h, pieces, D, lhs, FF, a[f"cw_{f}down"], ready, stream.at(load), (), later), hooks)
src/confl/config.py:4:FF = [128] * 4
src/confl/attn.py:23:    return mlp.steps(nc, a, s, h, pieces, D, lhs, [128], a["cw_o"], [(s.at_x, outs + 2 * h + 2)], stream.at(plan.WO), (1, 3), banks=(2, 3, 0, 1))
src/confl/conv.py:65:    mlp.down(mlp.steps(nc, a, s, h, pieces, D, lhs, [128], a["cw_pw2"], [(s.cv_act, 2 - h)], stream.at(plan.PW2), (1, 3), banks=CV), hooks)
src/build.py:72:            return self.name, self.prefix + name
src/siglip/ff.py:14:    mlp.down(mlp.steps(nc, a, s, h, (12 + 6 * h, 8 + 6 * h, 4), D, lhs, FF, a["sw_down"], ready, stream.at(plan.DOWN)), hooks)
src/siglip/config.py:4:FF = [128, 128, 128, 128, 26]
src/siglip/attn.py:31:    return mlp.steps(nc, a, s, h, (6 * h, 4 * h, 2 * h), D, lhs, [128, 128], a["sw_o"], ready, stream.at(plan.WO), (1, 4), banks=(2, 3, 0, 1))
~~~

src/siglip/attn.py line 31 gives banks 2, 3, 0 and 1; src/common/stream.py lines 4 to 10 show a ring of semaphores with counts by load order, but not what a load waits for before reuse. The ring stays open; does the changed kernel pass the check?

## Verdict

1. The change moves norm gains into weights and norm biases into bias columns, and reorders the sync loads.
2. Memory: sg_up (191968 to 201664) shares bytes with rowT, sg_qkv and key chunks. Chunks 3 and 4 wait for sct[1][1] at 2, which follows the second siglip down; chunks 5 and 6 for sct[0][1] at 3. iw_o over cw_qkv and cw_o now waits for sct[1][1] at 5, behind the h = 1 half of conv.project.
3. Banks: siglip projection uses 2, 3, 0, 1 (siglip/attn.py 31); attention's reads of 4 and 7 are awaited through at_x, so the folds there are clear. The A fold calls mlp.free on 2. The f2 fold does not, but conv.project uses 4, 7, 0, 1 and its last half waits cv_act 2, behind the bank 2 read (conv.py 62, 65). Later overwrites follow own.average's wait on own_dve, behind the adds.
4. Counts: nb_pe, nb_dve and ns_dve rise in order M, F1, A, C, F2; norm_in reaches 160 from ten loads.
5. Values: bias columns are adjacent; the sum enters before SCALE (qkv.py 24); weight sums read unscaled weights: for F1, A, C and F2 gains.add waits nb_pe before the scaling, and for M the scaling writes sg_up while the sums read sw_up.
6. Open: the ring's reuse wait in stream.py was not seen; load order sets each load's semaphore and count (lines 7 and 10); a failure there is judged unlikely. The heaviest risk, bank 2, closes.

Forecast: passes.

## The check

~~~text
tile_stack_siglip_confl_internlm.py: 42 modules, 1663 lines
Relative error of output 0 in the simulator: 3.753e-03
Relative error of output 1 in the simulator: 5.231e-03
Relative error of output 2 in the simulator: 6.570e-03
1 passed
~~~

## What the pass rests on

The check passed, with relative errors of 3.753e-03, 5.231e-03 and 6.570e-03, so no hazard fired, and the open point on the reuse of Stream's ring led to no failure. The wait for nb_pe in gains.add guards both the bank with the bias sums and the weights scaled in place. Does the check fail without it, and by which detector?

gains.add makes the vector engine wait for nb_pe, which the last bias matmul of a fold raises. The wait guards two things: the sums in PSUM, read by the add, and, for F1, A, C and F2, the unscaled weights, which gains.scale overwrites in place. For M and F1 the later wait of moments for own_pe likely gives the same order. For A in src/confl/qkv.py no such wait stands between. Without the nb_pe wait the vector engine likely reads bank 2 and rewrites cw_qkv while the matmuls, the copies of the f1 down step or the load still use them.

~~~diff
--- a/src/common/gains.py
+++ b/src/common/gains.py
@@ -19,7 +19,6 @@
             x = t.matmul(ps[0:rows, j : j + 1], w(c, j), a["bcol"][:, lo + c : lo + c + 1], start=c == 0, stop=c == k - 1, skip_group_check=True)
     done and x.then_inc(s.nb_pe, 1)
 def add(nc, s, norm, *pairs):
-    nc.vector.wait_ge(s.nb_pe, norm + 1)
     for cols, ps in pairs:
         x = nc.vector.tensor_tensor(cols, ps, cols, ALU.add)
     x.then_inc(s.nb_dve, 1)
~~~

The build should accept the kernel and the simulator should stop with a data race, likely a RaceCondition between the vector engine and the tensor engine on PSUM bank 2 or cw_qkv at the fold of A.

~~~text
tile_stack_siglip_confl_internlm.py: 42 modules, 1662 lines
E   concourse.bass_interp.WorkerRaceCondition: Worker process crashed during simulation: 1 (exit code 1), 2 (exit code 1), 3 (exit code 1), 4 (exit code 1), 5 (exit code 1), 6 (exit code 1), 7 (exit code 1), 8 (exit code 1)
E   Worker 1 raised bass_rust.PsumBankConflict: PSUM bank conflict (core 0): DVE READ(bank2) and the earlier PE WRITE(bank2) both use PSUM bank 2, partitions 0-31, and nothing orders them: the earlier instruction is PE instruction #702 and engine DVE is only synchronized with PE instructions through #692. Two engines may not access one 2048-byte PSUM bank within the same 32-partition quadrant at the same time, reads included and whether or not their bytes overlap (here partitions 0-127 on PE and 0-127 on DVE): the bank is one single-ported RAM per partition and the hardware does not arbitrate. On trn2 the NEFF runs to completion and NRT reports TRAINIUM_NC_ERROR_TYPE_PSUM_COLLISION (NRT_EXEC_COMPLETED_WITH_ERR, code 1004), a colliding read can return corrupted data and a colliding Activation or DVE write is mostly dropped; measured for every pairing of a PE write, an Activation read or write and a DVE read or write in one block, clean across quadrants and across banks. Order the two with a semaphore wait, or put them on different banks. (neuron-cc's scheduler fences such pairs, in a 
E   Prior Instruction I-1803 :  PE Matmult wait:S[up_act]>=14 out=[dt.float32@bank2_set:[[512, 128], [1, 512]]] in=[dt.bfloat16@timed_kernel/cw_f1down_201_set+1024:[[4096, 128], [1, 512]], dt.bfloat16@timed_kernel/hid0_137_set+384:[[1280, 128], [1, 128]]] start_tensor_calc=False stop_tensor_calc=False tile_size=(128, 128) tile_position=(0, 0)  layer=timed_kernel
E   Current Instruction I-1870 : DVE TensorTensor out=[dt.float32@timed_kernel/vecC_109_set+8:[[64, 128], [1, 3]]] in=[dt.float32@bank2_set:[[512, 128], [1, 3]], dt.float32@timed_kernel/vecC_109_set+8:[[64, 128], [1, 3]]] op=AluOpType.add  update:S[nb_dve]++1 layer=timed_kernel
E   Prior WRITE AP: PhysicalAccessPattern(ap=[[512, 128], [1, 512]], offset=0, dtype=dt.float32, dynamic_ap_info=None, memref='bank2', memsetref='bank2_set', shape_register=None, bass_ap=None)
E   Current READ AP: PhysicalAccessPattern(ap=[[512, 128], [1, 3]], offset=0, dtype=dt.float32, dynamic_ap_info=None, memref='bank2', memsetref='bank2_set', shape_register=None, bass_ap=None)
E   Prior Instruction Traceback:
E     File "test_sim_stack_siglip_confl_internlm.py", line 1161, in test_tile_stack_siglip_confl_internlm
E       _rtest()
E     File "test_sim_stack_siglip_confl_internlm.py", line 867, in test_tile_stack_siglip_confl_internlm
E       _ret = tile_stack_siglip_confl_internlm_kernel(tc, ins, outs)
E     File "src/main.py:6, in tile_stack_siglip_confl_internlm_kernel
E       schedule__run(tc, ins, outs)
E     File "src/schedule.py:171, in schedule__run
E       schedule__blocks(nc, a, s, stream, vs, vc, full)
E     File "src/schedule.py:57, in schedule__blocks
E       down1(0, {0: lambda: out(1, 1)})
E     File "src/schedule.py:55, in <lambda>
E       down1 = lambda h, hooks: confl_ff__down(nc, a, s, stream, h, "f1", 10 + 4 * h, (24 + 4 * h, 20 + 4 * h, 4), confl_plan__F1DOWN, hooks)
E     File "src/confl/ff.py:23, in confl_ff__down
E       common_mlp__down(common_mlp__steps(nc, a, s, h, pieces, confl_config__D, lhs, confl_config__FF, a[f"cw_{f}down"], ready, stream.at(load), (), later), hooks)
E     File "src/common/mlp.py:52, in common_mlp__down
E       step()
E     File "src/common/mlp.py:49, in <lambda>
E       return [lambda q=q, p=p: step(q, *p) for q, p in enumerate(common_mlp__pieces(D))]
E     File "src/common/mlp.py:40, in step
E       i = t.matmul(ps, lhs(m, u), w[0:rows, m, lo : lo + cols], start=m == 0, stop=m == len(sizes) - 1)
E   Current Instruction Traceback:
E     File "test_sim_stack_siglip_confl_internlm.py", line 1161, in test_tile_stack_siglip_confl_internlm
E       _rtest()
E     File "test_sim_stack_siglip_confl_internlm.py", line 867, in test_tile_stack_siglip_confl_internlm
E       _ret = tile_stack_siglip_confl_internlm_kernel(tc, ins, outs)
E     File "src/main.py:6, in tile_stack_siglip_confl_internlm_kernel
E       schedule__run(tc, ins, outs)
E     File "src/schedule.py:171, in schedule__run
E       schedule__blocks(nc, a, s, stream, vs, vc, full)
E     File "src/schedule.py:60, in schedule__blocks
E       confl_qkv__fold(nc, a, s, stream, C("b_q")[:, 0:3])
E     File "src/confl/qkv.py:17, in confl_qkv__fold
E       common_gains__add(nc, s, common_gains__A, (cols, a.f32(2, 3)))
E     File "src/common/gains.py:23, in common_gains__add
E       x = nc.vector.tensor_tensor(cols, ps, cols, common_gains__ALU.add)
E   (The other workers' errors are in this exception's `raised`, and on stderr.)
1 failed
~~~

## Why

In src/common/gains.py, bias raises nb_pe on the last bias matmul of a fold, and add makes the vector engine wait for nb_pe at norm + 1 before it reads the sums. src/schedule.py places the fold of A after down1(0), so this wait also puts the read behind the f1 down matmuls into PSUM bank 2. With the wait the check passed; without it Worker 1 raised PsumBankConflict: the vector engine's read of bank 2 was not ordered behind PE instruction #702, an f1 down matmul into that bank. The runs do not isolate the other four folds, the weights scaled in place, or the reordered loads.

Read before the verdict: src/common/plan.py:1-75, src/prologue.py:1-80, src/common/mlp.py:1-70, src/schedule.py:14-93, src/common/own.py:1-80, src/confl/qkv.py:1-75, src/confl/conv.py:10-85, src/common/attention.py:1-75.
